# Will this change to a Trainium2 kernel pass its check?

The kernel runs 3 model parts in a row (bertb, ebf, cerebras) on the 8 cores of one Trainium2 chip. It is written with Tile and Bass and kept as a source tree under src/, which a build step joins into one file. The check builds it, runs it in the instruction-level simulator with the race detector on, and compares the outputs with a reference. The source before the change passes.

## The change

~~~diff
--- a/src/bertb/ffn.py
+++ b/src/bertb/ffn.py
@@ -1,11 +1,15 @@
-from src.bertb.config import D, EPS, LOC, TILES, WIDE
+from src.bertb.config import LOC, WIDE
 from src.bertb.plan import B_DOWN, B_O
-from src.common import norm, stream, transpose
-from src.common.mm import accumulate, halves, pair
-from src.common.types import ACT, ALU
+from src.common import stream
+from src.common.mm import accumulate, pair
+from src.common.types import ACT
 from src.common.vec import column
+COLS = (slice(0, 64), slice(64, WIDE))
 ORDER = (1, 0)
-COLS = {0: slice(0, 64), 1: slice(64, WIDE)}
+def halves(k, i, bank):
+    if i:
+        return [pair(k.arena, bank, 128)[:, b] for b in range(2)]
+    return [k.arena.bank(bank, 64, 384, row0=64 * b) for b in range(2)]
 def pads(k, n):
     k.nc.gpsimd.memset(k.t["rows1"][:], 0.0).then_inc(k.s.pool, 1)
     for name in ("recv", "x1T", "hidT"):
@@ -18,47 +22,23 @@
     nc.tensor.wait_ge(s.first["rows0"], 32)
     nc.tensor.wait_ge(s.att["mx"], 2 * 16)
     for i in ORDER:
-        m = (64, 128)[i]
-        for b in range(2):
-            ps = pair(k.arena, 2 * i, m)[:, b]
-            nc.tensor.matmul(ps, t["ident"][0 : TILES[i][1], 0:m], t["own"][0 : TILES[i][1], i, 384 * b : 384 * b + 384], start=True, stop=False)
-            nc.tensor.matmul(ps, t["ones"][:, 0:m], t["rows0"][:, B_O + 384 * b : B_O + 384 * b + 384], start=False, stop=False)
+        rows, m = ((64, 64), (120, 128))[i]
+        for b, ps in enumerate(halves(k, i, 2 * i)):
+            part = slice(384 * b, 384 * b + 384)
+            accumulate(nc, ps, [(t["ident"][0:rows, 0:m], t["own"][0:rows, i, part])], stop=False)
+            accumulate(nc, ps, [(t["ones"][:, 0:m], t["rows0"][:, B_O + 384 * b : B_O + 384 * b + 384])], start=False, stop=False)
     for w in wo:
         stream.arrived(nc.tensor, s, w)
     nc.tensor.wait_ge(s.rx["mix0a"], 16)
     nc.tensor.wait_ge(s.rx["mix0b"], 16)
     nc.tensor.wait_ge(s.pool, n.pool)
     for i in ORDER:
-        m = (64, 128)[i]
         for r in range(8):
-            for b in range(2):
-                op = nc.tensor.matmul(
-                    pair(k.arena, 2 * i, m)[:, b], t["recv"][:, r, COLS[i]], wo[r % 2].tensor[:, r // 2, 384 * b : 384 * b + 384], start=False, stop=r == 7
-                )
+            for b, ps in enumerate(halves(k, i, 2 * i)):
+                w = wo[r % 2].tensor[:, r // 2, 384 * b : 384 * b + 384]
+                op = accumulate(nc, ps, [(t["recv"][:, r, COLS[i]], w)], start=False, stop=r == 7)
         op.then_inc(s.pe, 1)
     return n._replace(pe=n.pe + 2)
-def norm_a(k, n):
-    nc, s, t = k.nc, k.s, k.t
-    gain = [t["vec"][:, column("bertb_g_a") + c : column("bertb_g_a") + c + 1] for c in range(6)]
-    bias = [t["vec"][:, column("bertb_b_a") + c : column("bertb_b_a") + c + 1] for c in range(6)]
-    for o, i in enumerate(ORDER):
-        m = TILES[i][1]
-        nc.vector.wait_ge(s.pe, n.pe - 1 + o)
-        norm.stats(nc, s, n.dve + 3 * o, n.pool + 3 * o, pair(k.arena, 2 * i, m), t["stat"], m, 16 * i, EPS, t["par"])
-    for o, i in enumerate(ORDER):
-        m = TILES[i][1]
-        nc.scalar.wait_ge(s.pool, n.pool + 3 * o + 3)
-        norm.normalize(nc, s, halves(t["zhat"][0:m, i, :]), pair(k.arena, 2 * i, m), t["stat"], m, 16 * i)
-    for o, i in enumerate(ORDER):
-        first, m = TILES[i]
-        outs = [t["x1T"][:, c, first : first + m] for c in range(6)]
-        nc.tensor.wait_ge(s.act, n.act + o + 1)
-        transpose.to_psum(nc, s, k.arena, t["zhat"][:, i, :], t["ident"], m, (4 + 2 * o, 5 + 2 * o))
-        nc.vector.wait_ge(s.pe, n.pe + 2 * o + 1)
-        transpose.out_dve(nc, s, k.arena, outs, gain, bias, m, 4 + 2 * o)
-        nc.scalar.wait_ge(s.pe, n.pe + 2 * o + 2)
-        transpose.out_act(nc, s, k.arena, outs, gain, bias, m, 5 + 2 * o)
-    return n._replace(dve=n.dve + 12, pool=n.pool + 6, act=n.act + 8, pe=n.pe + 4)
 def up(k, n):
     nc, s, t = k.nc, k.s, k.t
     nc.tensor.wait_ge(s.dve, n.dve)
@@ -78,38 +58,20 @@
     nc, s, t = k.nc, k.s, k.t
     for i in ORDER:
         m = (64, 128)[i]
-        for b in range(2):
-            ps = pair(k.arena, 4 + 2 * i, m)[:, b]
-            nc.tensor.matmul(ps, t["ones"][:, 0:m], t["rows0"][:, B_DOWN + 384 * b : B_DOWN + 384 * b + 384], start=True, stop=False)
+        for b, ps in enumerate(halves(k, i, 4 + 2 * i)):
+            bias = t["rows0"][:, B_DOWN + 384 * b : B_DOWN + 384 * b + 384]
+            accumulate(nc, ps, [(t["ones"][:, 0:m], bias)], stop=False)
             for c in range(3):
-                x1 = t["x1T"][:, 3 * b + c, COLS[i]]
-                nc.tensor.matmul(ps[:, 128 * c : 128 * c + 128], x1, t["ident"][:], start=False, stop=False)
+                accumulate(nc, ps[:, 128 * c : 128 * c + 128], [(t["x1T"][:, 3 * b + c, COLS[i]], t["ident"][:])], start=False, stop=False)
     for h in range(24):
         w = k.u[f"bertb_down{h // 6}"]
         if h % 6 == 0:
             stream.arrived(nc.tensor, s, w)
         nc.tensor.wait_ge(s.act, n.act + h + 1)
         for i in ORDER:
-            m = (64, 128)[i]
-            for b in range(2):
-                op = nc.tensor.matmul(
-                    pair(k.arena, 4 + 2 * i, m)[:, b], t["hidT"][:, h, COLS[i]], w.tensor[:, h % 6, 384 * b : 384 * b + 384], start=False, stop=h == 23
-                )
+            for b, ps in enumerate(halves(k, i, 4 + 2 * i)):
+                op = accumulate(nc, ps, [(t["hidT"][:, h, COLS[i]], w.tensor[:, h % 6, 384 * b : 384 * b + 384])], start=False, stop=h == 23)
             if h == 23 or (h % 6 == 5 and i == ORDER[1]):
                 op.then_inc(s.pe, 1)
     return n._replace(pe=n.pe + 29, act=n.act + 24)
-def norm_m(k, n, i, pe):
-    nc, s, t = k.nc, k.s, k.t
-    m = TILES[i][1]
-    col = lambda c: t["stat"][0:m, 16 * i + c : 16 * i + c + 1]
-    ps, tmp = pair(k.arena, 4 + 2 * i, m), t[f"tmp{i}"][0:m, :]
-    nc.vector.wait_ge(s.first["bcast"], 32)
-    nc.vector.wait_ge(s.pe, pe)
-    norm.stats(nc, s, n.dve, n.pool, ps, t["stat"], m, 16 * i, EPS, t["par"], shift=False)
-    nc.vector.wait_ge(s.dve, n.dve + 3)
-    nc.vector.scalar_tensor_tensor(halves(tmp), ps, col(norm.MEAN), halves(t["gm_bm"][0:m, 0, :]), ALU.subtract, ALU.mult).then_inc(s.dve, 1)
-    nc.vector.wait_ge(s.dve, n.dve + 4)
-    nc.vector.wait_ge(s.pool, n.pool + 2)
-    nc.vector.scalar_tensor_tensor(t["y0"][0:m, i, :], tmp, col(norm.RSTD), t["gm_bm"][0:m, 1, :], ALU.mult, ALU.add).then_inc(s.dve, 1)
-    return n._replace(dve=n.dve + 5, pool=n.pool + 2)
 
--- a/src/bertb/load.py
+++ b/src/bertb/load.py
@@ -1,14 +1,15 @@
 from concourse import bass
 from src.bertb.config import D, SEG0, SEGS, WIN
-from src.bertb.plan import B_DOWN, B_O
+from src.bertb.plan import B_DOWN, B_O, PE_OUT
 def first_act(k):
-    nc, s, rows = k.nc, k.s, k.t["rows0"]
-    nc.scalar.wait_ge(s.dve, 1)
     for i, name in enumerate("kqv"):
         w = k.ins[f"bertb_w_{name}"][:, :].rearrange("(k p) n -> p k n", p=128)
-        nc.scalar.dma_start(out=k.t["wkqv"][:, i], in_=w).then_inc(s.first[f"w{name}"], 16)
+        k.nc.scalar.dma_start(out=k.t["wkqv"][:, i], in_=w).then_inc(k.s.first[f"w{name}"], 16)
+def first_pool(k):
+    k.nc.gpsimd.wait_ge(k.s.dve, 1)
+    for i, name in enumerate("kqv"):
         b = bass.AP(k.ins[f"bertb_b_{name}"], 0, [[192, 1], [1, 192]])
-        nc.scalar.dma_start(out=rows[0:1, 192 * i : 192 * i + 192], in_=b).then_inc(s.first["row"], 16)
+        k.nc.gpsimd.dma_start(out=k.t["rows0"][0:1, 192 * i : 192 * i + 192], in_=b).then_inc(k.s.first["row"], 16)
 def first_sync(k):
     nc, s = k.nc, k.s
     tiles = k.ins["bertb_x"][:, :].rearrange("(t p) d -> p t d", p=128)
@@ -21,6 +22,13 @@
         nc.sync.dma_start(out=k.t["rows0"][0:1, col : col + D], in_=bass.AP(k.ins[name], 0, [[D, 1], [1, D]])).then_inc(s.first["rows0"], 16)
     for i, name in enumerate(("bertb_g_m", "bertb_b_m")):
         nc.sync.dma_start(out=k.t["gm_bm"][:, i, :], in_=bass.AP(k.ins[name], 0, [[0, 120], [1, D]])).then_inc(s.first["bcast"], 16)
+def late_sync(k):
+    nc, s = k.nc, k.s
+    nc.sync.wait_ge(s.pe, PE_OUT)
+    for i, name in enumerate(("bertb_g_m", "bertb_b_m")):
+        for b in range(2):
+            src = bass.AP(k.ins[name], 384 * b, [[0, 64], [1, 384]])
+            nc.sync.dma_start(out=k.t["gm_bm0"][64 * b : 64 * b + 64, i, :], in_=src).then_inc(s.first["bcast0"], 16)
 def own_sync(k, pid):
     nc, s, x, own, pad = k.nc, k.s, k.ins["bertb_x"], k.t["own"], k.dram["xpad"]
     last = SEG0 + 256 * (SEGS - 1) - 4
--- /dev/null
+++ b/src/bertb/norms.py
@@ -0,0 +1,79 @@
+from src.bertb.config import EPS
+from src.common import norm, transpose
+from src.common.mm import cols, halves, pair
+from src.common.types import ALU
+from src.common.vec import column
+def stats0(k, n, ps, shift):
+    nc, s, stat = k.nc, k.s, k.t["stat"]
+    nc.vector.bn_stats(out=stat[:, 0:6], in_=ps).then_inc(s.dve, 1)
+    nc.vector.wait_ge(s.dve, n.dve + 1)
+    nc.vector.tensor_copy(stat[0:64, 6:12], stat[64:128, 0:6]).then_inc(s.dve, 1)
+    nc.vector.wait_ge(s.dve, n.dve + 2)
+    two = stat[0:64, 0:12].rearrange("p (a b) -> p a b", a=2)
+    nc.vector.bn_aggr(out=stat[0:64, norm.MEAN : norm.VAR + 1], in_=two).then_inc(s.dve, 1)
+    norm.rstd(nc, s, n.dve + 3, n.pool, stat, 64, 0, EPS, k.t["par"])
+    if shift:
+        norm.shift_op(nc, s, n.pool + 2, stat, 64, 0)
+    nc.vector.wait_ge(s.pool, n.pool + 2 + shift)
+    last = norm.SHIFT if shift else norm.RSTD
+    nc.vector.tensor_copy(stat[64:128, norm.MEAN : last + 1], stat[0:64, norm.MEAN : last + 1]).then_inc(s.dve, 1)
+def norm_a(k, n):
+    nc, s, t = k.nc, k.s, k.t
+    gain, bias = cols(t["vec"], column("bertb_g_a"), 6), cols(t["vec"], column("bertb_b_a"), 6)
+    x1, x0 = pair(k.arena, 2, 120), k.arena.bank(0, 128, 384)
+    nc.vector.wait_ge(s.pe, n.pe - 1)
+    norm.stats(nc, s, n.dve, n.pool, x1, t["stat"], 120, 16, EPS, t["par"], shift=False)
+    norm.apply(nc, s, n.dve + 3, n.pool + 2, halves(t["zhat1"][:]), x1, t["stat"], 120, 16)
+    nc.vector.wait_ge(s.pe, n.pe)
+    stats0(k, n._replace(dve=n.dve + 4, pool=n.pool + 2), x0, True)
+    nc.scalar.wait_ge(s.dve, n.dve + 8)
+    norm.normalize(nc, s, t["zhat0"][:], x0, t["stat"], 128, 0)
+    nc.tensor.wait_ge(s.dve, n.dve + 4)
+    transpose.to_psum(nc, s, k.arena, t["zhat1"], t["ident"], 120, (4, 5))
+    outs = [t["x1T"][:, c, 64:184] for c in range(6)]
+    nc.vector.wait_ge(s.pe, n.pe + 1)
+    transpose.out_dve(nc, s, k.arena, outs, gain, bias, 120, 4)
+    nc.scalar.wait_ge(s.pe, n.pe + 2)
+    transpose.out_act(nc, s, k.arena, outs, gain, bias, 120, 5)
+    nc.tensor.wait_ge(s.act, n.act + 1)
+    for c in range(3):
+        op = nc.tensor.transpose(k.arena.bank16(6 + c // 2, 128, 128, 128 * (c % 2)), t["zhat0"][:, 128 * c : 128 * c + 128], t["ident"][:])
+        if c:
+            op.then_inc(s.pe, 1)
+    for b in range(2):
+        nc.vector.wait_ge(s.pe, n.pe + 3 + b)
+        for c in ((0, 1), (2,))[b]:
+            for half in range(2):
+                src = k.arena.bank16(6 + b, 128, 64, 128 * (c % 2) + 64 * half)
+                chunk = c + 3 * half
+                nc.vector.tensor_scalar(t["x1T"][:, chunk, 0:64], src, gain[chunk], bias[chunk], ALU.mult, ALU.add).then_inc(s.dve, 1)
+    return n._replace(dve=n.dve + 17, pool=n.pool + 5, act=n.act + 4, pe=n.pe + 4)
+def norm_m1(k, n, pe):
+    nc, s, t = k.nc, k.s, k.t
+    ps = pair(k.arena, 6, 120)
+    nc.vector.wait_ge(s.first["bcast"], 32)
+    nc.vector.wait_ge(s.pe, pe)
+    norm.stats(nc, s, n.dve, n.pool, ps, t["stat"], 120, 16, EPS, t["par"], shift=False)
+    nc.vector.wait_ge(s.dve, n.dve + 3)
+    scale(k, n._replace(dve=n.dve + 3, pool=n.pool + 2), halves(t["tmp1"][:]), ps, halves(t["gm_bm"][:, 0, :]), t["stat"][0:120, 16:32])
+    nc.vector.scalar_tensor_tensor(
+        t["y0b"][:], t["tmp1"][:], t["stat"][0:120, 16 + norm.RSTD : 17 + norm.RSTD], t["gm_bm"][:, 1, :], ALU.mult, ALU.add
+    ).then_inc(s.dve, 1)
+    return n._replace(dve=n.dve + 5, pool=n.pool + 2)
+def norm_m0(k, n, pe):
+    nc, s, t = k.nc, k.s, k.t
+    ps = k.arena.bank(4, 128, 384)
+    nc.vector.wait_ge(s.first["bcast0"], 64)
+    nc.vector.wait_ge(s.pe, pe)
+    stats0(k, n, ps, False)
+    nc.vector.wait_ge(s.dve, n.dve + 4)
+    scale(k, n._replace(dve=n.dve + 4, pool=n.pool + 2), t["tmp0"][:], ps, t["gm_bm0"][:, 0, :], t["stat"][:, 0:16])
+    rstd = t["stat"][:, norm.RSTD : norm.RSTD + 1]
+    nc.vector.scalar_tensor_tensor(t["y0a"][:], t["tmp0"][:], rstd, t["gm_bm0"][:, 1, :], ALU.mult, ALU.add).then_inc(s.dve, 1)
+    return n._replace(dve=n.dve + 6, pool=n.pool + 2)
+def scale(k, n, tmp, ps, gain, stat):
+    nc, s = k.nc, k.s
+    nc.vector.scalar_tensor_tensor(tmp, ps, stat[:, norm.MEAN : norm.MEAN + 1], gain, ALU.subtract, ALU.mult).then_inc(s.dve, 1)
+    nc.vector.wait_ge(s.dve, n.dve + 1)
+    nc.vector.wait_ge(s.pool, n.pool)
+
--- a/src/bertb/output.py
+++ b/src/bertb/output.py
@@ -1,11 +1,12 @@
 from src.common import exchange
-SENDS = 4
+SENDS = 5
 def send(k, n):
     k.nc.gpsimd.wait_ge(k.s.dve, n.dve)
-    y0, out = k.t["y0"], k.dram["y0"]
+    y0a, y0b, out = k.t["y0a"], k.t["y0b"], k.dram["y0"]
     for rank, to_rank0 in exchange.arms(k):
-        to_rank0(out[64 * rank : 64 * rank + 64, :], y0[0:64, 0, :], "out0")
+        for b in range(2):
+            to_rank0(out[64 * rank : 64 * rank + 64, 384 * b : 384 * b + 384], y0a[64 * b : 64 * b + 64, :], "out0")
         for g in range(3):
             row = 512 + 256 * g + 32 * rank
-            to_rank0(out[row : row + 32, :], y0[40 * g + 4 : 40 * g + 36, 1, :], "out0")
+            to_rank0(out[row : row + 32, :], y0b[40 * g + 4 : 40 * g + 36, :], "out0")
 
--- a/src/bertb/plan.py
+++ b/src/bertb/plan.py
@@ -21,7 +21,8 @@
         ("gm_bm", [120, 2, D], BF16, 70208),
         ("pm", [128, 8], F32, 73280),
         ("nm", [128, 16], BF16, 73312),
-        ("y0", [120, 2, D], BF16, 73568),
+        ("y0a", [128, 384], BF16, 73568),
+        ("y0b", [120, D], BF16, 75104),
     ]
     over_xs = [
         ("pt", [128, 4, 512], BF16, 0),
@@ -31,10 +32,12 @@
         ("kept", [64, 2, 480], F32, 11680),
     ]
     ffn = [
-        ("zhat", [120, 2, D], BF16, 15360),
+        ("zhat0", [128, 384], BF16, 15360),
+        ("zhat1", [120, D], BF16, 16896),
         ("x1T", [128, 6, WIDE], BF16, 18432),
         ("hidT", [128, 24, WIDE], BF16, 20736),
-        ("tmp0", [120, D], F32, 15360),
+        ("tmp0", [128, 384], F32, 15360),
+        ("gm_bm0", [128, 2, 384], BF16, 33024),
         ("tmp1", [120, D], F32, 29952),
     ]
     return A.table(arena, A.WORK, A.END, first + over_xs + ffn)
--- a/src/common/consts.py
+++ b/src/common/consts.py
@@ -18,7 +18,7 @@
         ],
     )
 def load_id(nc, s, t):
-    nc.sync.dma_start(out=t["pid"][:], in_=bass.AP(nc.partition_id_tensor, 0, [[0, 128], [1, 1]])).then_inc(s.first["pid"], 16)
+    nc.gpsimd.dma_start(out=t["pid"][:], in_=bass.AP(nc.partition_id_tensor, 0, [[0, 128], [1, 1]])).then_inc(s.first["pid"], 16)
 def emit(nc, s, n, t):
     nc.vector.memset(t["rows0"][:], 0.0).then_inc(s.dve, 1)
     nc.vector.memset(t["vec_rows"][:], 0.0).then_inc(s.dve, 1)
--- a/src/common/norm.py
+++ b/src/common/norm.py
@@ -9,15 +9,22 @@
     nc.vector.bn_aggr(out=stat[0:m, base + MEAN : base + VAR + 1], in_=st).then_inc(s.dve, 1)
     rstd(nc, s, dve + 3, pool, stat, m, base, eps, par)
     if shift:
-        col = lambda c: stat[0:m, base + c : base + c + 1]
-        nc.gpsimd.wait_ge(s.pool, pool + 2)
-        nc.gpsimd.tensor_scalar(col(SHIFT), col(MEAN), col(RSTD), -1.0, ALU.mult, ALU.mult).then_inc(s.pool, 1)
+        shift_op(nc, s, pool + 2, stat, m, base)
 def rstd(nc, s, dve, pool, stat, m, base, eps, par):
     col = lambda c: stat[0:m, base + c : base + c + 1]
     nc.gpsimd.wait_ge(s.dve, dve)
     nc.gpsimd.tensor_scalar(col(VAR), col(VAR), eps, None, ALU.add).then_inc(s.pool, 1)
     nc.gpsimd.wait_ge(s.pool, pool + 1)
     nc.gpsimd.tensor_tensor(col(RSTD), col(VAR), par[0:m, 4:5], ALU.pow).then_inc(s.pool, 1)
+def shift_op(nc, s, pool, stat, m, base):
+    col = lambda c: stat[0:m, base + c : base + c + 1]
+    nc.gpsimd.wait_ge(s.pool, pool)
+    nc.gpsimd.tensor_scalar(col(SHIFT), col(MEAN), col(RSTD), -1.0, ALU.mult, ALU.mult).then_inc(s.pool, 1)
+def apply(nc, s, dve, pool, out, x, stat, m, base):
+    col = lambda c: stat[0:m, base + c : base + c + 1]
+    nc.vector.wait_ge(s.dve, dve)
+    nc.vector.wait_ge(s.pool, pool)
+    nc.vector.tensor_scalar(out, x, col(MEAN), col(RSTD), ALU.subtract, ALU.mult).then_inc(s.dve, 1)
 def normalize(nc, s, out, x, stat, m, base):
     col = lambda c: stat[0:m, base + c : base + c + 1]
     nc.scalar.activation(out=out, in_=x, func=ACT.Identity, bias=col(SHIFT), scale=col(RSTD)).then_inc(s.act, 1)
--- a/src/common/sems.py
+++ b/src/common/sems.py
@@ -14,7 +14,7 @@
     done: object
 ATT = ("sc", "mx", "nm", "rw", "rc", "st", "ex", "av", "mv")
 RX = ("mix0a", "mix0b", "key0", "key1", "val0", "val1", "hand", "seg2", "mix2a", "mix2b", "row2a", "row2b", "sum2a", "sum2b", "out0", "out1", "out2a", "out2b")
-FIRST = ("pid", "wk", "wq", "wv", "x0", "x1", "x2", "x3", "x4", "vec", "row", "rows0", "xpad", "own", "bcast", "pbpad", "row1", "row2", "vec2", "xs2", "ebf_bias0", "ebf_bias1")
+FIRST = ("pid", "wk", "wq", "wv", "x0", "x1", "x2", "x3", "x4", "vec", "row", "rows0", "xpad", "own", "bcast", "bcast0", "pbpad", "row1", "row2", "vec2", "xs2", "ebf_bias0", "ebf_bias1")
 def alloc(tc):
     new = tc.alloc_semaphore
     return Sems(
--- a/src/ebf/gate.py
+++ b/src/ebf/gate.py
@@ -26,9 +26,7 @@
         nc.scalar.wait_ge(s.pe, n.pe + i + 1 + (i >= SUM_AT) + (i >= VAR_AT))
         dst = t["uT"][:, h - 12, :] if h >= 12 else t["aT"][:, h, :]
         nc.scalar.activation(out=dst, in_=ps, func=ACT.Gelu_apprx_tanh, bias=bias[h]).then_inc(s.act, 1)
-    nc.tensor.wait_ge(s.dve, n.dve + 5)
-    accumulate(nc, k.arena.bank(4, 128, LOC), [(t["ones_f"][0:LOC, :], t["diag_g"][:])]).then_inc(s.pe, 1)
-    return n._replace(pe=n.pe + 27, act=n.act + 24, dve=n.dve + 5, pool=n.pool + 1)
+    return n._replace(pe=n.pe + 26, act=n.act + 24, dve=n.dve + 5, pool=n.pool + 1)
 def sum_channels(k, n):
     k.nc.tensor.wait_ge(k.s.act, n.act + 12)
     ones = k.t["ones"][:, 0:128]
@@ -56,7 +54,9 @@
     nc.vector.tensor_scalar(t["diag_g"][:], t["ident"][0:LOC, 0:LOC], t["var_g"][:, 1:2], None, ALU.mult).then_inc(s.dve, 1)
 def scale(k, n):
     nc, s, t = k.nc, k.s, k.t
-    nc.vector.wait_ge(s.pe, n.pe)
+    nc.tensor.wait_ge(s.dve, n.dve)
+    accumulate(nc, k.arena.bank(4, 128, LOC), [(t["ones_f"][0:LOC, :], t["diag_g"][:])]).then_inc(s.pe, 1)
+    nc.vector.wait_ge(s.pe, n.pe + 1)
     nc.vector.tensor_tensor(t["cT"][:], t["cT"][:], everywhere(k.arena.bank(4, 128, LOC)), ALU.mult).then_inc(s.dve, 1)
     gain, bias = cols(t["vec"], column("ebf_g_s"), 12), cols(t["vec"], column("ebf_b_s"), 12)
     nc.vector.wait_ge(s.dve, n.dve + 1)
@@ -69,5 +69,5 @@
     nc.vector.wait_ge(s.act, n.act + 5)
     for side, edge in ((2, slice(0, 4)), (3, slice(LOC - 4, LOC))):
         nc.vector.tensor_scalar(t["uT"][:, :, edge], t["uT"][:, :, edge], t["par"][:, side : side + 1], None, ALU.mult).then_inc(s.dve, 1)
-    return n._replace(dve=n.dve + 10, act=n.act + 5)
+    return n._replace(pe=n.pe + 1, dve=n.dve + 10, act=n.act + 5)
 
--- a/src/ebf/hand.py
+++ b/src/ebf/hand.py
@@ -10,16 +10,15 @@
     exchange.gather(k, k.dram["y1_all"][:, :], x, "seg2", "R p f -> S (R p) f")
     nc.vector.wait_ge(s.dve, n.dve)
     nc.vector.wait_ge(s.act, n.act)
-    norm.stats(nc, s, n.dve, n.pool, halves(x), t["stat"], m, 0, EPS, t["par"])
-    nc.scalar.wait_ge(s.pool, n.pool + 3)
-    norm.normalize(nc, s, t["xhat3"][:], x, t["stat"], m, 0)
-    nc.tensor.wait_ge(s.act, n.act + 1)
+    norm.stats(nc, s, n.dve, n.pool, halves(x), t["stat"], m, 0, EPS, t["par"], shift=False)
+    norm.apply(nc, s, n.dve + 3, n.pool + 2, t["xhat3"][:], x, t["stat"], m, 0)
+    nc.tensor.wait_ge(s.dve, n.dve + 4)
     for c in range(6):
         op = nc.tensor.transpose(k.arena.bank16(0, 128, m, m * c), t["xhat3"][:, 128 * c : 128 * c + 128], t["ident"][0:m, 0:m])
     op.then_inc(s.pe, 1)
     nc.vector.wait_ge(s.pe, n.pe + 1)
     nc.vector.tensor_copy(t["hand_own"][:].rearrange("p c q -> p (c q)"), k.arena.bank16(0, 128, 6 * m)).then_inc(s.dve, 1)
-    nc.gpsimd.wait_ge(s.dve, n.dve + 4)
+    nc.gpsimd.wait_ge(s.dve, n.dve + 5)
     exchange.gather(k, t["hand_all"][:].rearrange("p r c q -> p r (c q)"), t["hand_own"][:].rearrange("p c q -> p (c q)"), "hand", "R p f -> S p R f")
-    return n._replace(dve=n.dve + 4, pool=n.pool + 3, act=n.act + 1, pe=n.pe + 1)
+    return n._replace(dve=n.dve + 5, pool=n.pool + 2, pe=n.pe + 1)
 
--- a/src/ebf/merge.py
+++ b/src/ebf/merge.py
@@ -45,7 +45,7 @@
     for b in range(2):
         ps = pair(k.arena, 4, 128)[:, b]
         part = slice(384 * b, 384 * b + 384)
-        accumulate(nc, ps, [(t["sel"][:], t["y0"][0:LOC, 1, part])], stop=False)
+        accumulate(nc, ps, [(t["sel"][:], t["y0b"][:, part])], stop=False)
         accumulate(nc, ps, [(t["ones"][:, 0:128], t["rows1"][:, B_MERGE + 384 * b : B_MERGE + 384 * b + 384])], start=False, stop=False)
     for g in range(3):
         for c in range(4 * g, 4 * g + 4):
--- a/src/ebf/mlp.py
+++ b/src/ebf/mlp.py
@@ -8,11 +8,11 @@
     nc, s, t = k.nc, k.s, k.t
     x = pair(k.arena, 4, OWN)
     nc.vector.wait_ge(s.pe, n.pe)
-    norm.stats(nc, s, n.dve, n.pool, x, t["stat"], OWN, 0, EPS, t["par"])
-    nc.scalar.wait_ge(s.pool, n.pool + 3)
-    norm.normalize(nc, s, halves(t["xhat2"][:]), x, t["stat"], OWN, 0)
+    norm.stats(nc, s, n.dve, n.pool, x, t["stat"], OWN, 0, EPS, t["par"], shift=False)
+    norm.apply(nc, s, n.dve + 3, n.pool + 2, halves(t["xhat2"][:]), x, t["stat"], OWN, 0)
+    nc.scalar.wait_ge(s.dve, n.dve + 4)
     nc.scalar.copy(halves(t["x2"][:]), x).then_inc(s.act, 1)
-    nc.tensor.wait_ge(s.act, n.act + 1)
+    nc.tensor.wait_ge(s.dve, n.dve + 4)
     transpose.to_psum(nc, s, k.arena, t["xhat2"], t["ident"], OWN, (0, 1))
     outs = [t["h2T"][:, c, :] for c in range(6)]
     gain, bias = cols(t["vec"], column("ebf_g_m"), 6), cols(t["vec"], column("ebf_b_m"), 6)
@@ -20,7 +20,7 @@
     transpose.out_dve(nc, s, k.arena, outs, gain, bias, OWN, 0)
     nc.scalar.wait_ge(s.pe, n.pe + 2)
     transpose.out_act(nc, s, k.arena, outs, gain, bias, OWN, 1)
-    return n._replace(dve=n.dve + 6, pool=n.pool + 3, act=n.act + 5, pe=n.pe + 2)
+    return n._replace(dve=n.dve + 7, pool=n.pool + 2, act=n.act + 4, pe=n.pe + 2)
 def up(k, n):
     nc, s, t = k.nc, k.s, k.t
     bias = cols(t["vec"], column("ebf_b_mup"), 12)
--- a/src/ebf/norm_in.py
+++ b/src/ebf/norm_in.py
@@ -4,12 +4,11 @@
 from src.ebf.config import EPS, LOC
 def emit(k, n):
     nc, s, t = k.nc, k.s, k.t
-    x = t["y0"][0:LOC, 1, :]
+    x = t["y0b"][:]
     nc.vector.wait_ge(s.dve, n.dve)
-    norm.stats(nc, s, n.dve, n.pool, halves(x), t["stat"], LOC, 16, EPS, t["par"])
-    nc.scalar.wait_ge(s.pool, n.pool + 3)
-    norm.normalize(nc, s, t["xhat"][:], x, t["stat"], LOC, 16)
-    nc.tensor.wait_ge(s.act, n.act + 1)
+    norm.stats(nc, s, n.dve, n.pool, halves(x), t["stat"], LOC, 16, EPS, t["par"], shift=False)
+    norm.apply(nc, s, n.dve + 3, n.pool + 2, t["xhat"][:], x, t["stat"], LOC, 16)
+    nc.tensor.wait_ge(s.dve, n.dve + 4)
     transpose.to_psum(nc, s, k.arena, t["xhat"], t["ident"], LOC, (0, 1))
     nc.vector.wait_ge(s.pe, n.pe + 1)
     nc.scalar.wait_ge(s.pe, n.pe + 2)
@@ -18,5 +17,5 @@
         gain, bias = cols(t["vec"], column(g), 6), cols(t["vec"], column(b), 6)
         transpose.out_dve(nc, s, k.arena, outs, gain, bias, LOC, 0)
         transpose.out_act(nc, s, k.arena, outs, gain, bias, LOC, 1)
-    return n._replace(dve=n.dve + 9, pool=n.pool + 3, act=n.act + 7, pe=n.pe + 2)
+    return n._replace(dve=n.dve + 10, pool=n.pool + 2, act=n.act + 6, pe=n.pe + 2)
 
--- a/src/ebf/plan.py
+++ b/src/ebf/plan.py
@@ -8,8 +8,9 @@
 PE_KEYS = PE_NORM + 2
 PE_VALUES = PE_KEYS + 6
 PE_GATE = PE_VALUES + 2
-PE_QUERIES = PE_GATE + 27
-PE_ATTEND = PE_QUERIES + 6
+PE_QUERIES = PE_GATE + 26
+PE_SCALE = PE_QUERIES + 6
+PE_ATTEND = PE_SCALE + 1
 PE_PROJECT = PE_ATTEND + 7
 PE_MERGE = PE_PROJECT + 8
 PE_NORM_M = PE_MERGE + 4
@@ -70,7 +71,7 @@
     ]
     for b, done in ((2, 6), (3, 12), (0, 19), (1, 26)):
         out.append(Unit(f"ebf_in{b}", [128, 6, D], by_chunks(w("in", D * b, D * b + D), 3), PE_GATE + done))
-    out.append(Unit("ebf_q", [128, 6, D], by_chunks(w("q", 0, D), 3), PE_ATTEND))
+    out.append(Unit("ebf_q", [128, 6, D], by_chunks(w("q", 0, D), 3), PE_SCALE))
     for b in range(2):
         window = lambda q: bass.AP(pbpad, pid * -32 + (736 - 256 * (2 - q) + 6 * b * PB), [[1, 40], [PB, 6], [1, D]])
         parts = [(slice(40 * q, 40 * q + 40), window(q)) for q in range(3)]
--- a/src/schedule.py
+++ b/src/schedule.py
@@ -1,5 +1,5 @@
 from contextlib import ExitStack
-from src.bertb import attend, ffn, load, output, project
+from src.bertb import attend, ffn, load, norms, output, project
 from src.bertb import plan as bertb_plan
 from src.cerebras import attend as cer_attend
 from src.cerebras import load as cer_load
@@ -43,6 +43,7 @@
     load.first_act(k)
     load.first_sync(k)
     n = consts.emit(nc, s, n, t)
+    load.first_pool(k)
     load.rows_sync(k)
     load.own_sync(k, pid)
     vec.load(nc, s, k.ins, t["vec_rows"])
@@ -58,27 +59,28 @@
     n = attend.send_a(k, n)
     attend.send_b(k)
     n = ffn.pads(k, n)
+    load.late_sync(k)
     ebf_load.rows(k, n.pool)
     n = taps.merge(k, n)
     n = ffn.project(k, n)
     stream.load(nc, s, [u for u in k.u.values() if bertb_plan.PE_OUT < u.after <= ebf_plan.PE_ATTEND])
-    n = ffn.norm_a(k, n)
+    n = norms.norm_a(k, n)
     before_up = n
     ffn.up(k, n)
     n = ffn.down(k, before_up)
-    n = ffn.norm_m(k, n, 1, bertb_plan.PE_END - 1)
+    n = norms.norm_m1(k, n, bertb_plan.PE_END - 1)
     return taps.select(k, n)
 def ebf(k, n, pid):
     n = norm_in.emit(k, n)
     n = ebf_project.keys(k, n)
     n = ebf_project.values(k, n)
     ebf_project.send(k, n)
-    n = ffn.norm_m(k, n, 0, bertb_plan.PE_END)
+    n = norms.norm_m0(k, n, bertb_plan.PE_END)
     output.send(k, n)
     n = gate.up(k, n)
+    n = ebf_project.queries(k, n)
     n = gate.scale(k, n)
     n = taps.late_pads(k, n)
-    n = ebf_project.queries(k, n)
     n = ebf_attend.emit(k, n)
     n = cer_load.zero(k, n)
     cer_load.rows(k, n, pid)
~~~

## Review

The diff moves tiles in the table of src/bertb/plan.py: tmp0 becomes 128 by 384, gm_bm0 is placed at 33024, zhat1 at 16896, y0a and y0b replace y0. Which tiles of that table share bytes with them, and what are the counts PE_OUT and PE_END?

~~~text
$ cat -n src/bertb/plan.py | sed -n '1,75p'
1	from concourse import bass
2	from src.bertb.config import D, HALF, LOC, T, WIDE
3	from src.common import arena as A
4	from src.common.stream import Unit, by_chunks
5	from src.common.types import BF16, F32
6	PAD = T + 8
7	def tensors(arena):
8	    first = [
9	        ("xs", [128, 10, D], BF16, 0),
10	        ("xT", [128, 6, PAD], BF16, 15360),
11	        ("wkqv", [128, 3, 6, 192], BF16, 30816),
12	        ("ka", [128, T], BF16, 42336),
13	        ("kb", [128, T], BF16, 44896),
14	        ("qa", [128, T], BF16, 47456),
15	        ("qbn", [64, PAD], BF16, 50016),
16	        ("qb", [128, 8 * HALF], BF16, 52608),
17	        ("vab", [128, 10, 2, 128], BF16, 54080),
18	        ("recv", [128, 8, WIDE], BF16, 59200),
19	        ("rows0", [128, 2112], BF16, 62272),
20	        ("own", [120, 2, D], BF16, 67136),
21	        ("gm_bm", [120, 2, D], BF16, 70208),
22	        ("pm", [128, 8], F32, 73280),
23	        ("nm", [128, 16], BF16, 73312),
24	        ("y0", [120, 2, D], BF16, 73568),
25	    ]
26	    over_xs = [
27	        ("pt", [128, 4, 512], BF16, 0),
28	        ("mixa", [64, PAD], BF16, 4096),
29	        ("send", [128, 8, LOC], BF16, 6688),
30	        ("rinv", [64, 512], F32, 9632),
31	        ("kept", [64, 2, 480], F32, 11680),
32	    ]
33	    ffn = [
34	        ("zhat", [120, 2, D], BF16, 15360),
35	        ("x1T", [128, 6, WIDE], BF16, 18432),
36	        ("hidT", [128, 24, WIDE], BF16, 20736),
37	        ("tmp0", [120, D], F32, 15360),
38	        ("tmp1", [120, D], F32, 29952),
39	    ]
40	    return A.table(arena, A.WORK, A.END, first + over_xs + ffn)
41	PE_PROJECT, PE_VEC, PE_ATTEND, PE_OUT, PE_NORM, PE_UP, PE_DOWN, PE_END = 0, 16, 19, 22, 24, 28, 52, 57
42	ATT = {"sc": 32, "mx": 32, "nm": 16, "rw": 16, "rc": 5, "st": 50, "ex": 50, "av": 50, "mv": 5}
43	B_KQV, B_O, B_DOWN = 0, 576, 1344
44	def units(ins):
45	    wo, up, down = ins["bertb_w_o"], ins["bertb_w_up"], ins["bertb_w_down"]
46	    lo, hi = slice(0, 64), slice(64, 128)
47	    out = []
48	    for h in range(2):
49	        a = bass.AP(wo, 128 * h * D, [[D, 64], [192 * D, 4], [1, D]])
50	        b = bass.AP(wo, 64 * D, [[D, 64], [192 * D, 4], [1, D]])
51	        out.append(Unit(f"bertb_wo{h}", [128, 4, D], [(lo, a), (hi, b)], PE_NORM))
52	    for b in range(4):
53	        src = up[:, 768 * b : 768 * b + 768].rearrange("(k p) n -> p k n", p=128)
54	        out.append(Unit(f"bertb_up{b}", [128, 6, 768], by_chunks(src, 3), PE_UP + 6 * b + 6))
55	    for b in range(4):
56	        src = down[768 * b : 768 * b + 768, :].rearrange("(k p) n -> p k n", p=128)
57	        out.append(Unit(f"bertb_down{b}", [128, 6, D], by_chunks(src, 3), PE_DOWN + b + 1 + b // 3))
58	    return out
~~~

Lines 34 to 38 place tmp1 at 29952 with 3072 bytes, so it ends at 33024, where gm_bm0 (2 x 384 x 2 = 1536) would begin, inside wkqv at 30816. Which further tables place tiles, and which lines name wkqv, PE_OUT, y0, zhat or gm_bm?

~~~text
$ grep -rnE 'wkqv|PE_OUT|A\.table\(|"y0"|"zhat|gm_bm|"tmp0"|"rows0"|"stat",|\[\"y0|"row"|"pid"' src
src/ebf/norm_in.py:7:    x = t["y0"][0:LOC, 1, :]
src/ebf/merge.py:48:        accumulate(nc, ps, [(t["sel"][:], t["y0"][0:LOC, 1, part])], stop=False)
src/ebf/plan.py:23:    diagonals = A.table(arena, A.DIAG, A.WORK, [("dg7", [128, 12, 7, 128], BF16, 0), ("dg3", [128, 12, 3, 128], BF16, 21504)])
src/ebf/plan.py:24:    return diagonals | A.table(
src/schedule.py:26:        shapes = {"y0": [1280, 768], "y1": [768, 768], "y1_all": [256, 768], "xpad": [264, 768], "pbpad": [12, ebf_plan.PB]}
src/schedule.py:31:        done = {(k.s.done, 1): [dram["y0"][:]], (k.s.done, 2): [dram["y1"][:]], (k.s.done, 3): [t["y2_all0"][:]]}
src/schedule.py:51:    stream.load(nc, s, [u for u in k.u.values() if u.after <= bertb_plan.PE_OUT])
src/schedule.py:64:    stream.load(nc, s, [u for u in k.u.values() if bertb_plan.PE_OUT < u.after <= ebf_plan.PE_ATTEND])
src/common/consts.py:5:    return A.table(
src/common/consts.py:14:            ("pid", [128, 1], U32, 3872),
src/common/consts.py:17:            ("stat", [128, 32], F32, 3968),
src/common/consts.py:21:    nc.sync.dma_start(out=t["pid"][:], in_=bass.AP(nc.partition_id_tensor, 0, [[0, 128], [1, 1]])).then_inc(s.first["pid"], 16)
src/common/consts.py:23:    nc.vector.memset(t["rows0"][:], 0.0).then_inc(s.dve, 1)
src/common/consts.py:35:    nc.vector.wait_ge(s.first["pid"], 16)
src/common/consts.py:36:    nc.vector.tensor_copy(pid_f[:], t["pid"][:]).then_inc(s.dve, 1)
src/common/consts.py:37:    nc.vector.tensor_scalar(t["bit"][:], t["pid"][:], 1, None, ALU.bitwise_and).then_inc(s.dve, 1)
src/common/sems.py:17:FIRST = ("pid", "wk", "wq", "wv", "x0", "x1", "x2", "x3", "x4", "vec", "row", "rows0", "xpad", "own", "bcast", "pbpad", "row1", "row2", "vec2", "xs2", "ebf_bias0", "ebf_bias1")
src/cerebras/plan.py:9:PE_OUT = PE_ATTEND + 9
src/cerebras/plan.py:10:PE_NORM = PE_OUT + 2
src/cerebras/plan.py:17:    return A.table(
src/bertb/output.py:5:    y0, out = k.t["y0"], k.dram["y0"]
src/bertb/project.py:22:    rows = k.t["rows0"][0:1, B_KQV : B_KQV + 576].rearrange("p (i c) -> p i c", i=3)
src/bertb/project.py:23:    nc.vector.wait_ge(s.first["row"], 48)
src/bertb/project.py:25:    for i, (w, p) in enumerate([(rows, 1)] + [(k.t["wkqv"][:, i], 128) for i in range(3)]):
src/bertb/project.py:64:        accumulate(nc, ps, [(t["wkqv"][:, j, i, 0:128], t["xT"][:, i, lo : lo + size]) for i in range(6)], stop=False)
src/bertb/project.py:65:        bias = t["rows0"][:, B_KQV + 192 * j : B_KQV + 192 * j + 128]
src/bertb/project.py:89:        accumulate(nc, ps, [(t["xT"][:, j, lo + 128 * i : lo + 128 * i + 128], t["wkqv"][:, 2, j, 0:128]) for j in range(6)], stop=False)
src/bertb/project.py:90:        op = accumulate(nc, ps, [(t["ones"][:, 0:128], t["rows0"][:, B_KQV + 384 : B_KQV + 512])], start=False)
src/bertb/plan.py:11:        ("wkqv", [128, 3, 6, 192], BF16, 30816),
src/bertb/plan.py:19:        ("rows0", [128, 2112], BF16, 62272),
src/bertb/plan.py:21:        ("gm_bm", [120, 2, D], BF16, 70208),
src/bertb/plan.py:24:        ("y0", [120, 2, D], BF16, 73568),
src/bertb/plan.py:34:        ("zhat", [120, 2, D], BF16, 15360),
src/bertb/plan.py:37:        ("tmp0", [120, D], F32, 15360),
src/bertb/plan.py:40:    return A.table(arena, A.WORK, A.END, first + over_xs + ffn)
src/bertb/plan.py:41:PE_PROJECT, PE_VEC, PE_ATTEND, PE_OUT, PE_NORM, PE_UP, PE_DOWN, PE_END = 0, 16, 19, 22, 24, 28, 52, 57
src/bertb/ffn.py:18:    nc.tensor.wait_ge(s.first["rows0"], 32)
src/bertb/ffn.py:25:            nc.tensor.matmul(ps, t["ones"][:, 0:m], t["rows0"][:, B_O + 384 * b : B_O + 384 * b + 384], start=False, stop=False)
src/bertb/ffn.py:51:        norm.normalize(nc, s, halves(t["zhat"][0:m, i, :]), pair(k.arena, 2 * i, m), t["stat"], m, 16 * i)
src/bertb/ffn.py:56:        transpose.to_psum(nc, s, k.arena, t["zhat"][:, i, :], t["ident"], m, (4 + 2 * o, 5 + 2 * o))
(48 lines in all)
~~~

Lines 25, 64 and 89 of src/bertb/project.py touch wkqv, and src/ebf/plan.py:24 opens a second table. Taken from those grep hits: which engine makes the last access of wkqv, and which pe count closes it?

~~~text
$ cat -n src/bertb/project.py | sed -n '14,93p'
14	    for head in range(2):
15	        nc.gpsimd.memset(t["vab"][:, :, head, HEAD:], 1.0).then_inc(s.pool, 1)
16	    nc.gpsimd.wait_ge(s.pool, n.pool + 6)
17	    for name in ("ka", "kb"):
18	        nc.gpsimd.memset(t[name][64:65, :], 1.0).then_inc(s.pool, 1)
19	    return n._replace(pool=n.pool + 8)
20	def select(k, n):
21	    nc, s, par = k.nc, k.s, k.t["par"]
22	    rows = k.t["rows0"][0:1, B_KQV : B_KQV + 576].rearrange("p (i c) -> p i c", i=3)
23	    nc.vector.wait_ge(s.first["row"], 48)
24	    nc.vector.wait_ge(s.dve, n.dve)
25	    for i, (w, p) in enumerate([(rows, 1)] + [(k.t["wkqv"][:, i], 128) for i in range(3)]):
26	        if i:
27	            nc.vector.wait_ge(s.first["w" + "kqv"[i - 1]], 16)
28	        nc.vector.tensor_scalar(w[:, :, 0:64], w[:, :, 0:64], par[0:p, 1:2], None, ALU.mult).then_inc(s.dve, 1)
29	        nc.vector.wait_ge(s.dve, n.dve + 2 * i + 1)
30	        nc.vector.scalar_tensor_tensor(w[:, :, 0:64], w[:, :, 128:192], par[0:p, 0:1], w[:, :, 0:64], ALU.mult, ALU.add).then_inc(s.dve, 1)
31	def transposes(k, n, lo, hi):
32	    nc, s, t = k.nc, k.s, k.t
33	    for i in range(lo, hi):
34	        bank = i % 4
35	        nc.tensor.wait_ge(s.first[f"x{i // 2}"], 16)
36	        if i >= 4:
37	            nc.tensor.wait_ge(s.act if i % 2 else s.dve, (n.act if i % 2 else n.dve) + evacs(i - 4))
38	        for c in range(6):
39	            op = nc.tensor.transpose(k.arena.bank16(bank, 128, 128, 128 * c), t["xs"][:, i, 128 * c : 128 * c + 128], t["ident"][:])
40	        op.then_inc(s.pe, 1)
41	        src = k.arena.bank16(bank, 128, 768).rearrange("p (c q) -> p c q", c=6)
42	        dst = t["xT"][:, :, 128 * i : 128 * i + 128]
43	        pe = n.pe + i + 2 * (i // 4) + 1
44	        if i % 2:
45	            nc.scalar.wait_ge(s.pe, pe)
46	            nc.scalar.copy(dst, src).then_inc(s.act, 1)
47	        else:
48	            nc.vector.wait_ge(s.pe, pe)
49	            nc.vector.tensor_copy(dst, src).then_inc(s.dve, 1)
50	def evacs(i):
51	    return i // 2 + 1 + 2 * (i // 4) + (SELECT if i % 2 == 0 and i >= 4 else 0)
52	def chunk(k, n, c):
53	    nc, s, t = k.nc, k.s, k.t
54	    lo, size = CHUNKS[c]
55	    done = min(4 * c + 4, 10)
56	    for j in range(2):
57	        g = 2 * c + j
58	        if c == 0:
59	            nc.tensor.wait_ge(s.dve, n.dve + 2 + 4 + 2 * j)
60	        if j == 0:
61	            nc.tensor.wait_ge(s.act, n.act + done // 2 + g)
62	            nc.tensor.wait_ge(s.dve, n.dve + done // 2 + g + (SELECT if c else 0))
63	        ps = k.arena.bank(4 + g % 4, 128, size)
64	        accumulate(nc, ps, [(t["wkqv"][:, j, i, 0:128], t["xT"][:, i, lo : lo + size]) for i in range(6)], stop=False)
65	        bias = t["rows0"][:, B_KQV + 192 * j : B_KQV + 192 * j + 128]
66	        accumulate(nc, ps, [(bias, t["ones"][:, 0:size])], start=False).then_inc(s.pe, 1)
67	        nc.vector.wait_ge(s.pe, n.pe + done + g + 1)
68	        nc.scalar.wait_ge(s.pe, n.pe + done + g + 1)
69	        a, b = (t["ka"], t["kb"]) if j == 0 else (t["qa"], t["qbn"])
70	        scale = 0.125 if j else 1.0
71	        nc.vector.tensor_scalar(a[0:64, lo : lo + size], ps[0:64], scale, None, ALU.mult).then_inc(s.dve, 1)
72	        nc.scalar.activation(out=b[0:64, lo : lo + size], in_=ps[64:128], func=ACT.Copy, scale=scale).then_inc(s.act, 1)
73	def emit(k, n):
74	    k.nc.tensor.wait_ge(k.s.pool, 4)
75	    for c in range(3):
76	        transposes(k, n, 4 * c, min(4 * c + 4, 10))
77	        if c == 0:
78	            select(k, n._replace(dve=n.dve + 2))
79	        chunk(k, n, c)
80	    return n._replace(pe=n.pe + 16, act=n.act + 11, dve=n.dve + 11 + SELECT)
81	def values(k, n, c):
82	    nc, s, t = k.nc, k.s, k.t
83	    lo, size = CHUNKS[c]
84	    tiles = size // 128
85	    if c == 2:
86	        nc.tensor.wait_ge(s.act, n.act + 1)
87	    for i in range(tiles):
88	        ps = k.arena.bank(4 + c % 2, 128, 128, 128 * i)
89	        accumulate(nc, ps, [(t["xT"][:, j, lo + 128 * i : lo + 128 * i + 128], t["wkqv"][:, 2, j, 0:128]) for j in range(6)], stop=False)
90	        op = accumulate(nc, ps, [(t["ones"][:, 0:128], t["rows0"][:, B_KQV + 384 : B_KQV + 512])], start=False)
91	    op.then_inc(s.pe, 1)
92	    nc.scalar.wait_ge(s.pe, n.pe + c + 1)
93	    v = k.arena.bank(4 + c % 2, 128, size).rearrange("p (i h c) -> p i h c", i=tiles, h=2)
~~~

Which tiles of the second table, opened at src/ebf/plan.py:24, lie over 33024 to 34560, and what are the counts around PE_GATE?

~~~text
$ cat -n src/ebf/plan.py | sed -n '1,80p'
1	from concourse import bass
2	from src.bertb import plan as before
3	from src.common import arena as A
4	from src.common.stream import Unit, by_chunks
5	from src.common.types import BF16, F32
6	from src.ebf.config import D, LOC, MID, OWN
7	PE_NORM = before.PE_END
8	PE_KEYS = PE_NORM + 2
9	PE_VALUES = PE_KEYS + 6
10	PE_GATE = PE_VALUES + 2
11	PE_QUERIES = PE_GATE + 27
12	PE_ATTEND = PE_QUERIES + 6
13	PE_PROJECT = PE_ATTEND + 7
14	PE_MERGE = PE_PROJECT + 8
15	PE_NORM_M = PE_MERGE + 4
16	PE_UP = PE_NORM_M + 2
17	PE_DOWN = PE_UP + 12
18	PE_HAND = PE_DOWN + 1
19	PE_END = PE_HAND + 1
20	B_V, B_MERGE, B_DOWN = 0, 768, 1536
21	PB = 1552
22	def tensors(arena):
23	    diagonals = A.table(arena, A.DIAG, A.WORK, [("dg7", [128, 12, 7, 128], BF16, 0), ("dg3", [128, 12, 3, 128], BF16, 21504)])
24	    return diagonals | A.table(
25	        arena, A.WORK, A.END,
26	        [
27	            ("rows1", [128, 2304], BF16, 0),
28	            ("mixn", [128, D], BF16, 4608),
29	            ("mixT1", [128, 6, LOC], BF16, 6144),
30	            ("aT", [128, 12, LOC], BF16, 9632),
31	            ("uT", [128, 12, LOC], BF16, 12512),
32	            ("cT", [128, 12, LOC], BF16, 15392),
33	            ("sq", [128, 12, LOC], BF16, 18272),
34	            ("mean_g", [128, LOC], F32, 21152),
35	            ("var_g", [LOC, 2], F32, 21632),
36	            ("diag_g", [LOC, LOC], F32, 27840),
37	            ("gated", [128, 12, MID], BF16, 22112),
38	            ("pairT", [128, 12, MID], BF16, 24576),
39	            ("mT", [128, 12, 128], BF16, 15392),
40	            ("ones_f", [128, 128], F32, 27328),
41	            ("prob", [128, 2, D], BF16, 29344),
42	            ("probT", [128, 2, 6, 128], BF16, 32416),
43	            ("key_all", [128, 8, 6, OWN], BF16, 35648),
44	            ("value_all", [128, 6, D], BF16, 44864),
45	            ("xhat", [LOC, D], BF16, 54080),
46	            ("haT", [128, 6, LOC], BF16, 55616),
47	            ("hgT", [128, 6, LOC], BF16, 57056),
48	            ("key_own", [128, 6, OWN], BF16, 58496),
49	            ("value_own", [OWN, D], BF16, 59648),
50	            ("qT", [128, 6, 128], BF16, 61184),
51	            ("x2", [OWN, D], BF16, 65792),
52	            ("xhat2", [OWN, D], BF16, 67328),
53	            ("h2T", [128, 6, OWN], BF16, 68864),
54	            ("hid1T", [128, 12, 128], BF16, 18464),
55	            ("y1", [OWN, D], BF16, 61184),
56	            ("hand_all", [128, 8, 6, 32], BF16, 62720),
57	            ("max_sum", [LOC, 24], F32, 28320),
58	            ("sel", [LOC, 128], BF16, 27040),
59	            ("ha_own", [128, 6, 128], BF16, 68672),
60	            ("xhat3", [32, D], BF16, 54080),
61	            ("hand_own", [128, 6, 32], BF16, 58496),
62	        ],
63	    )
64	def units(ins, pbpad, pid):
65	    w = lambda name, c0, c1: ins[f"ebf_w_{name}"][:, c0:c1].rearrange("(k p) n -> p k n", p=128)
66	    rows = lambda name, r0, r1: ins[f"ebf_w_{name}"][r0:r1, :].rearrange("(k p) n -> p k n", p=128)
67	    out = [
68	        Unit("ebf_k", [128, 6, D], by_chunks(w("k", 0, D), 3), PE_VALUES),
69	        Unit("ebf_v", [128, 6, D], by_chunks(w("v", 0, D), 3), PE_GATE),
70	    ]
71	    for b, done in ((2, 6), (3, 12), (0, 19), (1, 26)):
72	        out.append(Unit(f"ebf_in{b}", [128, 6, D], by_chunks(w("in", D * b, D * b + D), 3), PE_GATE + done))
73	    out.append(Unit("ebf_q", [128, 6, D], by_chunks(w("q", 0, D), 3), PE_ATTEND))
74	    for b in range(2):
75	        window = lambda q: bass.AP(pbpad, pid * -32 + (736 - 256 * (2 - q) + 6 * b * PB), [[1, 40], [PB, 6], [1, D]])
76	        parts = [(slice(40 * q, 40 * q + 40), window(q)) for q in range(3)]
77	        out.append(Unit(f"ebf_bias{b}", [LOC, 6, D], parts[0:2], PE_ATTEND + 2 + 4 * b, parts[2]))
78	    for b in range(2):
79	        out.append(Unit(f"ebf_out{b}", [128, 6, D], by_chunks(rows("out", D * b, D * b + D), 3), PE_PROJECT))
80	    out.append(Unit("ebf_o", [128, 6, D], by_chunks(w("o", 0, D), 3), PE_MERGE))
~~~

The wkqv accesses after select are PE reads, the last ones in values, and probT (32416 to 35488) lies over gm_bm0. Open are PE_OUT, bank 0 rows 64 to 128 now opened by project, probT, bank 4, the out0 counts and the pool queue. From the wait on att mx in the diff: what does attend do with values?

~~~text
$ cat -n src/bertb/attend.py | sed -n '62,141p'
62	        nc.scalar.wait_ge(att["av"], e - RING + 1)
63	    nc.scalar.activation(out=k.t["pt"][:, e % RING, 0:nq], in_=k.arena.bank(4 + e % 2, 128, nq), func=ACT.Exp).then_inc(att["ex"], 1)
64	def product(k, c, i):
65	    nc, att = k.nc, k.s.att
66	    head, _, nq = CHUNKS[c]
67	    e = N_KEY * c + i
68	    values, exps = k.t["vab"][:, i, "ab".index(head), :], k.t["pt"][:, e % RING, 0:nq]
69	    accumulate(
70	        nc, k.arena.bank(mix_bank(c), 128, nq), [(values, exps)], start=i == 0, stop=i == N_KEY - 1, after=(att["ex"], e + 1)
71	    ).then_inc(att["av"], 1)
72	def inverse(k, n, c):
73	    nc, s, att, t = k.nc, k.s, k.s.att, k.t
74	    nq = CHUNKS[c][2]
75	    nc.scalar.wait_ge(att["av"], N_KEY * (c + 1))
76	    if c:
77	        nc.scalar.wait_ge(att["mv"], c)
78	    nc.scalar.activation(out=t["rinv"][:, 0:nq], in_=k.arena.bank(mix_bank(c), 64, nq, row0=64), func=ACT.Ln).then_inc(s.act, 1)
79	    nc.scalar.wait_ge(s.act, n.act + 2 * c + 1)
80	    nc.scalar.activation(out=t["rinv"][:, 0:nq], in_=t["rinv"][:, 0:nq], func=ACT.Exp, scale=-1.0).then_inc(s.act, 1)
81	def mix(k, n, c):
82	    nc, s, att, t = k.nc, k.s, k.s.att, k.t
83	    head, q0, nq = CHUNKS[c]
84	    num, rinv = k.arena.bank(mix_bank(c), 64, nq), t["rinv"][:, 0:nq]
85	    nc.vector.wait_ge(s.act, n.act + 2 * c + 2)
86	    if head == "a":
87	        nc.vector.tensor_tensor(t["mixa"][:, q0 : q0 + nq], num, rinv, ALU.mult).then_inc(att["mv"], 1)
88	        return
89	    dve = n.dve + 2 * (c - 3)
90	    for half in range(2):
91	        nc.vector.tensor_scalar(t["kept"][:, half, 0:nq], rinv, t["par"][0:64, 1 - half : 2 - half], None, ALU.mult).then_inc(s.dve, 1)
92	    for half in range(2):
93	        nc.vector.wait_ge(s.dve, dve + 1 + half)
94	        out = t["send"][64:128]
95	        if q0 == 0:
96	            out, by = out[:, :, 32 * half : 32 * half + 32], lambda ap: ap.rearrange("p (r q) -> p r q", r=8)
97	        else:
98	            out = out[:, :, 64:].rearrange("p r (g q) -> p g r q", g=3)[:, :, :, 20 * half : 20 * half + 20]
99	            by = lambda ap: ap.rearrange("p (g r q) -> p g r q", g=3, r=8)
100	        op = nc.vector.tensor_tensor(out, by(num), by(t["kept"][:, half, 0:nq]), ALU.mult)
101	    op.then_inc(att["mv"], 1)
102	HALVES = [(c, u, half) for c in range(len(CHUNKS)) for u in range(len(units(c))) for half in range(2)]
103	EARLY = 8
104	def step(j):
105	    return (j - EARLY) * 27 // 20 if j < 28 else 2 * j - 28
106	def ahead(c, i):
107	    out = [(score, *HALVES[j]) for j in range(EARLY, len(HALVES)) if step(j) == N_KEY * c + i]
108	    if i >= 8 and c + 1 < len(CHUNKS):
109	        u = len(units(c + 1))
110	        out += [(turn, c + 1, j) for j in range(u) if (j == u - 1) == (i == 9)]
111	    return out
112	def run(k, item):
113	    item[0](k, *item[1:])
114	    if item[0] is score and item[3] == 1:
115	        negate(k, *item[1:3])
116	def emit(k, n):
117	    nc, s = k.nc, k.s
118	    nc.tensor.wait_ge(s.act, n.act)
119	    nc.tensor.wait_ge(s.dve, n.dve)
120	    nc.tensor.wait_ge(s.pool, 12)
121	    nc.scalar.preload_act_table_set("natural_log_exp_and_others")
122	    nc.scalar.wait_ge(s.pe, n.pe)
123	    nc.vector.wait_ge(s.pe, n.pe)
124	    nc.vector.memset(k.t["mixa"][:, T:], 0.0)
125	    for c in range(3):
126	        for half in HALVES[2 * c : 2 * c + 2]:
127	            run(k, (score, *half))
128	        project.values(k, n, c)
129	    turn(k, 0, 0)
130	    turn(k, 0, 1)
131	    row_copy(k, 0)
132	    for half in HALVES[6:EARLY]:
133	        run(k, (score, *half))
134	    nc.tensor.wait_ge(s.act, n.act + 3)
135	    n = n._replace(pe=n.pe + 3, act=n.act + 3)
136	    for c in range(len(CHUNKS)):
137	        turned(k, c, 0)
138	        turned(k, c, 1)
139	        for i in range(N_KEY):
140	            exponential(k, c, i)
141	            if i == 1 and c:
~~~

Lines 125 to 128 and 135 put the three values increments at the end of the count 22, after all wkqv matmuls in PE order, so the PE_OUT wait of late_sync follows them. Bank 0 was not shown. From mix_bank, turn and score here: which banks do they use, and what does att mx count against the readers of bank 0?

~~~text
$ cat -n src/bertb/attend.py | sed -n '8,62p'
8	N_KEY = T // 128
9	N_UNIT = sum(-(-q // 128) for _, _, q in CHUNKS)
10	RING = 4
11	def units(c):
12	    _, q0, nq = CHUNKS[c]
13	    return [(q0 + u, min(128, nq - u)) for u in range(0, nq, 128)]
14	def unit0(c):
15	    return sum(len(units(i)) for i in range(c))
16	def mix_bank(c):
17	    return 7 - c % 2
18	def score(k, c, u, half):
19	    nc, att = k.nc, k.s.att
20	    head, (q, m) = CHUNKS[c][0], units(c)[u]
21	    j = 2 * (unit0(c) + u) + half
22	    banks = k.arena.bank(2 * (j % 2), m, 1024).rearrange("p (b x) -> p b x", b=2)
23	    for b in range(2):
24	        key = 640 * half + 320 * b
25	        after = (att["mx"], j - 1) if j >= 2 and b == 0 else None
26	        op = accumulate(nc, banks[:, b, 0:320], [(k.t[f"q{head}"][:, q : q + m], k.t[f"k{head}"][:, key : key + 320])], after=after)
27	    op.then_inc(att["sc"], 1)
28	    nc.vector.wait_ge(att["sc"], j + 1)
29	    nc.vector.tensor_reduce(k.t["pm"][0:m, j % 8 : j % 8 + 1], banks[:, :, 0:320], AX.XY, ALU.max).then_inc(att["mx"], 1)
30	def negate(k, c, u):
31	    nc, att = k.nc, k.s.att
32	    m, g = units(c)[u][1], unit0(c) + u
33	    nc.vector.wait_ge(att["mx"], 2 * g + 2)
34	    if g >= 8:
35	        nc.vector.wait_ge(att["rw"], g - 7)
36	    nc.vector.tensor_reduce(k.t["nm"][0:m, g % 8 : g % 8 + 1], k.t["pm"][0:m, 2 * g % 8 : 2 * g % 8 + 2], AX.X, ALU.max, negate=True).then_inc(att["nm"], 1)
37	def turn(k, c, u):
38	    nc, att = k.nc, k.s.att
39	    m, g = units(c)[u][1], unit0(c) + u
40	    nc.tensor.wait_ge(att["nm"], g + 1)
41	    if u == 0 and c >= 2:
42	        nc.tensor.wait_ge(att["mv"], c - 1)
43	    row = k.arena.bank(mix_bank(c), 1, m, 128 * u, row0=64)
44	    nc.tensor.matmul(row, k.t["nm"][0:m, g % 8 : g % 8 + 1], k.t["ident"][0:m, 0:m], start=True, stop=True).then_inc(att["rw"], 1)
45	def row_copy(k, c):
46	    head, q0, nq = CHUNKS[c]
47	    k.nc.scalar.wait_ge(k.s.att["rw"], unit0(c + 1))
48	    k.nc.scalar.copy(k.t[f"q{head}"][64:65, q0 : q0 + nq], k.arena.bank(mix_bank(c), 1, nq, row0=64)).then_inc(k.s.att["rc"], 1)
49	def turned(k, c, i):
50	    nc, att = k.nc, k.s.att
51	    head, q0, nq = CHUNKS[c]
52	    e = N_KEY * c + i
53	    if i == 0:
54	        nc.tensor.wait_ge(att["rc"], c + 1)
55	    keys, queries = k.t[f"k{head}"][:, 128 * i : 128 * i + 128], k.t[f"q{head}"][:, q0 : q0 + nq]
56	    accumulate(nc, k.arena.bank(4 + e % 2, 128, nq), [(keys, queries)], after=(att["ex"], e - 1) if e >= 2 else None).then_inc(att["st"], 1)
57	def exponential(k, c, i):
58	    nc, att = k.nc, k.s.att
59	    nq, e = CHUNKS[c][2], N_KEY * c + i
60	    nc.scalar.wait_ge(att["st"], e + 1)
61	    if e >= RING:
62	        nc.scalar.wait_ge(att["av"], e - RING + 1)
~~~

Score lines 22 to 29 put banks 0 to 3 under DVE reduces counted by att mx, so the wait of 32 in project covers all of bank 0. Open: bank 4 rows 64 to 128 until norm_m0, and the move of queries before scale. Which banks, counts and tiles do keys, values and queries of ebf_project use?

~~~text
$ cat -n src/ebf/project.py | sed -n '1,70p'
1	from src.common import exchange, stream
2	from src.common.mm import accumulate, cols, pair
3	from src.common.types import ACT, ALU
4	from src.common.vec import column
5	from src.ebf.config import D, LOC, OWN, own
6	from src.ebf.plan import B_V
7	def keys(k, n):
8	    nc, s, t = k.nc, k.s, k.t
9	    w = k.u["ebf_k"]
10	    stream.arrived(nc.tensor, s, w)
11	    nc.tensor.wait_ge(s.dve, n.dve - 3)
12	    nc.tensor.wait_ge(s.act, n.act - 3)
13	    bias = cols(t["vec"], column("ebf_b_k"), 6)
14	    for m in range(6):
15	        free = (s.act if m % 2 else s.dve, (n.act if m % 2 else n.dve) + m // 2) if m >= 2 else None
16	        ps = k.arena.bank(2 + m % 2, 128, LOC)
17	        accumulate(nc, ps, [(w.tensor[:, c, 128 * m : 128 * m + 128], t["haT"][:, c, :]) for c in range(6)], after=free).then_inc(s.pe, 1)
18	        dst = t["key_own"][:, m, :].rearrange("p (g q) -> p g q", g=3)
19	        if m % 2:
20	            nc.scalar.wait_ge(s.pe, n.pe + m + 1)
21	            nc.scalar.activation(out=dst, in_=own(ps), func=ACT.Identity, bias=bias[m]).then_inc(s.act, 1)
22	        else:
23	            nc.vector.wait_ge(s.pe, n.pe + m + 1)
24	            nc.vector.tensor_scalar(dst, own(ps), bias[m], None, ALU.add).then_inc(s.dve, 1)
25	    return n._replace(pe=n.pe + 6, dve=n.dve + 3, act=n.act + 3)
26	def values(k, n):
27	    nc, s, t = k.nc, k.s, k.t
28	    w = k.u["ebf_v"]
29	    stream.arrived(nc.tensor, s, w)
30	    nc.tensor.wait_ge(s.first["row1"], 48)
31	    nc.vector.tensor_copy(t["ha_own"][:, :, 0:OWN].rearrange("p c (g q) -> p c g q", g=3), t["haT"][:].rearrange("p c (g q) -> p c g q", g=3)[:, :, :, 4:36]).then_inc(s.dve, 1)
32	    nc.tensor.wait_ge(s.dve, n.dve + 1)
33	    nc.tensor.wait_ge(s.pool, n.pool)
34	    for b in range(2):
35	        ps = pair(k.arena, 6, 128)[:, b]
36	        part = slice(384 * b, 384 * b + 384)
37	        accumulate(nc, ps, [(t["ones"][:, 0:128], t["rows1"][:, B_V + 384 * b : B_V + 384 * b + 384])], stop=False)
38	        accumulate(nc, ps, [(t["ha_own"][:, c, :], w.tensor[:, c, part]) for c in range(6)], start=False).then_inc(s.pe, 1)
39	    nc.vector.wait_ge(s.pe, n.pe + 1)
40	    nc.vector.tensor_copy(t["value_own"][:, 0:384], pair(k.arena, 6, OWN)[:, 0]).then_inc(s.dve, 1)
41	    nc.scalar.wait_ge(s.pe, n.pe + 2)
42	    nc.scalar.copy(t["value_own"][:, 384:], pair(k.arena, 6, OWN)[:, 1]).then_inc(s.act, 1)
43	    return n._replace(pe=n.pe + 2, dve=n.dve + 2, act=n.act + 1)
44	def send(k, n):
45	    nc, s, t = k.nc, k.s, k.t
46	    nc.gpsimd.wait_ge(s.tx, 32)
47	    for i in range(2):
48	        nc.gpsimd.wait_ge(s.dve, n.dve - 3 + i)
49	        nc.gpsimd.wait_ge(s.act, n.act - 3 + 2 * i)
50	        part = slice(3 * i, 3 * i + 3)
51	        to, mine = t["key_all"][:, :, part].rearrange("p r m q -> p r (m q)"), t["key_own"][:, part].rearrange("p m q -> p (m q)")
52	        exchange.gather(k, to, mine, f"key{i}", "R p f -> S p R f")
53	    nc.gpsimd.wait_ge(s.dve, n.dve)
54	    nc.gpsimd.wait_ge(s.act, n.act)
55	    for i in range(2):
56	        part = slice(384 * i, 384 * i + 384)
57	        exchange.gather(k, t["value_all"][:, :, part], t["value_own"][:, part], f"val{i}", "R (g i) f -> S (R i) g f", g=6)
58	def queries(k, n):
59	    nc, s, t = k.nc, k.s, k.t
60	    w = k.u["ebf_q"]
61	    stream.arrived(nc.tensor, s, w)
62	    bias = cols(t["vec"], column("ebf_b_q"), 6)
63	    for m in range(6):
64	        ps, free = k.arena.bank(6 + m % 2, 128, LOC), (s.act, n.act + m - 1) if m >= 2 else None
65	        accumulate(nc, ps, [(w.tensor[:, c, 128 * m : 128 * m + 128], t["haT"][:, c, :]) for c in range(6)], after=free).then_inc(s.pe, 1)
66	        nc.scalar.wait_ge(s.pe, n.pe + m + 1)
67	        nc.scalar.activation(out=t["qT"][:, m, 0:LOC], in_=ps, func=ACT.Identity, bias=bias[m], scale=0.125).then_inc(s.act, 1)
68	    return n._replace(pe=n.pe + 6, act=n.act + 6)
~~~

Keys use banks 2 and 3, values 6 and 7, so bank 4 is free of both. Line 64 gives queries no wait before the first write of banks 6 and 7, and queries now precedes the PE wait on s.dve that gate.up ended with. Which banks does gate read, with which engine, and what did that wait imply?

~~~text
$ cat -n src/ebf/gate.py | sed -n '1,74p'
1	from src.common import stream
2	from src.common.mm import accumulate, cols
3	from src.common.types import ACT, ALU
4	from src.common.vec import column
5	from src.ebf.config import CH, EPS, LOC
6	ORDER = tuple(range(12, 24)) + tuple(range(12))
7	SUM_AT, VAR_AT = 13, 20
8	def up(k, n):
9	    nc, s, t = k.nc, k.s, k.t
10	    bias = cols(t["vec"], column("ebf_b_in"), 24)
11	    for i, h in enumerate(ORDER):
12	        if i == SUM_AT:
13	            sum_channels(k, n)
14	            center(k, n)
15	        if i == VAR_AT:
16	            variance(k, n)
17	        w = k.u[f"ebf_in{h // 6}"]
18	        if h % 6 == 0:
19	            stream.arrived(nc.tensor, s, w)
20	        if i < 4:
21	            nc.tensor.wait_ge(s.dve, n.dve)
22	            nc.tensor.wait_ge(s.act, n.act)
23	        ps, free = k.arena.bank(i % 4, 128, LOC), (s.act, n.act + i - 3) if i >= 4 else None
24	        weights = lambda c: w.tensor[:, c, 128 * (h % 6) : 128 * (h % 6) + 128]
25	        accumulate(nc, ps, [(weights(c), t["hgT"][:, c, :]) for c in range(6)], after=free).then_inc(s.pe, 1)
26	        nc.scalar.wait_ge(s.pe, n.pe + i + 1 + (i >= SUM_AT) + (i >= VAR_AT))
27	        dst = t["uT"][:, h - 12, :] if h >= 12 else t["aT"][:, h, :]
28	        nc.scalar.activation(out=dst, in_=ps, func=ACT.Gelu_apprx_tanh, bias=bias[h]).then_inc(s.act, 1)
29	    nc.tensor.wait_ge(s.dve, n.dve + 5)
30	    accumulate(nc, k.arena.bank(4, 128, LOC), [(t["ones_f"][0:LOC, :], t["diag_g"][:])]).then_inc(s.pe, 1)
31	    return n._replace(pe=n.pe + 27, act=n.act + 24, dve=n.dve + 5, pool=n.pool + 1)
32	def sum_channels(k, n):
33	    k.nc.tensor.wait_ge(k.s.act, n.act + 12)
34	    ones = k.t["ones"][:, 0:128]
35	    accumulate(k.nc, k.arena.bank(4, 128, LOC), [(ones, k.t["uT"][:, c, :]) for c in range(12)]).then_inc(k.s.pe, 1)
36	def everywhere(stat):
37	    return stat.unsqueeze(1).broadcast_to([128, 12, LOC])
38	def center(k, n):
39	    nc, s, t = k.nc, k.s, k.t
40	    nc.vector.wait_ge(s.pe, n.pe + SUM_AT + 1)
41	    nc.vector.tensor_scalar(t["mean_g"][:], k.arena.bank(4, 128, LOC), 1.0 / CH, None, ALU.mult).then_inc(s.dve, 1)
42	    nc.vector.wait_ge(s.dve, n.dve + 1)
43	    nc.vector.tensor_tensor(t["cT"][:], t["uT"][:], everywhere(t["mean_g"][:]), ALU.subtract).then_inc(s.dve, 1)
44	    nc.vector.wait_ge(s.dve, n.dve + 2)
45	    nc.vector.tensor_tensor(t["sq"][:], t["cT"][:], t["cT"][:], ALU.mult).then_inc(s.dve, 1)
46	def variance(k, n):
47	    nc, s, t = k.nc, k.s, k.t
48	    nc.tensor.wait_ge(s.dve, n.dve + 3)
49	    var = k.arena.bank(5, LOC, 1)
50	    accumulate(nc, var, [(t["sq"][:, c, :], t["ones"][:, 0:1]) for c in range(12)]).then_inc(s.pe, 1)
51	    nc.vector.wait_ge(s.pe, n.pe + VAR_AT + 2)
52	    nc.vector.tensor_scalar(t["var_g"][:, 0:1], var, 1.0 / CH, EPS, ALU.mult, ALU.add).then_inc(s.dve, 1)
53	    nc.gpsimd.wait_ge(s.dve, n.dve + 4)
54	    nc.gpsimd.tensor_tensor(t["var_g"][:, 1:2], t["var_g"][:, 0:1], t["par"][0:LOC, 4:5], ALU.pow).then_inc(s.pool, 1)
55	    nc.vector.wait_ge(s.pool, n.pool + 1)
56	    nc.vector.tensor_scalar(t["diag_g"][:], t["ident"][0:LOC, 0:LOC], t["var_g"][:, 1:2], None, ALU.mult).then_inc(s.dve, 1)
57	def scale(k, n):
58	    nc, s, t = k.nc, k.s, k.t
59	    nc.vector.wait_ge(s.pe, n.pe)
60	    nc.vector.tensor_tensor(t["cT"][:], t["cT"][:], everywhere(k.arena.bank(4, 128, LOC)), ALU.mult).then_inc(s.dve, 1)
61	    gain, bias = cols(t["vec"], column("ebf_g_s"), 12), cols(t["vec"], column("ebf_b_s"), 12)
62	    nc.vector.wait_ge(s.dve, n.dve + 1)
63	    nc.scalar.wait_ge(s.dve, n.dve + 1)
64	    for c in range(7):
65	        nc.vector.tensor_scalar(t["uT"][:, c, :], t["cT"][:, c, :], gain[c], bias[c], ALU.mult, ALU.add).then_inc(s.dve, 1)
66	    for c in range(7, 12):
67	        nc.scalar.activation(out=t["uT"][:, c, :], in_=t["cT"][:, c, :], func=ACT.Identity, bias=bias[c], scale=gain[c]).then_inc(s.act, 1)
68	    nc.vector.wait_ge(s.dve, n.dve + 8)
69	    nc.vector.wait_ge(s.act, n.act + 5)
70	    for side, edge in ((2, slice(0, 4)), (3, slice(LOC - 4, LOC))):
71	        nc.vector.tensor_scalar(t["uT"][:, :, edge], t["uT"][:, :, edge], t["par"][:, side : side + 1], None, ALU.mult).then_inc(s.dve, 1)
72	    return n._replace(dve=n.dve + 10, act=n.act + 5)
~~~

Gate uses banks 0 to 5, and its waits at lines 21 and 22 cover the values reads of 6 and 7 as well as norm_m0 on bank 4; diag_g keeps the s.dve wait in scale. Following late_pads and SENDS in the diff: who writes probT, who waits on tx and counts SENDS, and where does src use gpsimd.dma_start?

~~~text
$ grep -rnE 'late_pads|SENDS|s\.tx|\["probT"\]|\["prob"\]|\["mT"\]|"tx"|\["qT"\]|\["x2"\]|gpsimd\.dma_start|"out0"|s\.first\["(pid|row)"\]' src
src/ebf/output.py:2:SENDS = 3
src/ebf/hand.py:7:    nc.gpsimd.wait_ge(s.tx, 96)
src/ebf/mlp.py:14:    nc.scalar.copy(halves(t["x2"][:]), x).then_inc(s.act, 1)
src/ebf/mlp.py:44:        accumulate(nc, ps, [(t["ident"][0:OWN, :], t["x2"][:, part])], stop=False)
src/ebf/project.py:46:    nc.gpsimd.wait_ge(s.tx, 32)
src/ebf/project.py:67:        nc.scalar.activation(out=t["qT"][:, m, 0:LOC], in_=ps, func=ACT.Identity, bias=bias[m], scale=0.125).then_inc(s.act, 1)
src/ebf/merge.py:55:        out = t["mT"][:, 4 * g : 4 * g + 4, 0:OWN]
src/ebf/merge.py:70:            op = accumulate(nc, pair(k.arena, 4, 128)[:, b], [(t["mT"][:, c, :], w[:, 384 * b : 384 * b + 384])], start=False, stop=c == 11)
src/ebf/taps.py:24:def late_pads(k, n):
src/ebf/attend.py:25:        op = accumulate(nc, ps[:, 256 * g : 256 * g + 256], [(rows_of(t["qT"], h)[:, h // 2, :], keys)], start=False, stop=g != 0)
src/ebf/attend.py:35:        out=t["prob"][0:LOC, h % 2, :], in_=k.arena.bank(2 * (h % 2), LOC, 768), func=ACT.Exp, bias=t["max_sum"][:, h : h + 1],
src/ebf/attend.py:45:        op = nc.tensor.transpose(k.arena.bank16(4 + h % 2, 128, 128, 128 * g), t["prob"][:, h % 2, 128 * g : 128 * g + 128], t["ident"][:])
src/ebf/attend.py:53:    dst, src = t["probT"][:, h % 2].rearrange("p g q -> p (g q)"), k.arena.bank16(4 + h % 2, 128, 768)
src/ebf/attend.py:65:    accumulate(nc, ps, [(t["probT"][:, h % 2, g, :], t["value_all"][:, g, HEAD * h : HEAD * h + HEAD]) for g in range(6)]).then_inc(att["av"], 1)
src/ebf/attend.py:69:    nc.vector.memset(t["prob"][96:128], 0.0).then_inc(s.dve, 1)
src/schedule.py:80:    n = taps.late_pads(k, n)
src/schedule.py:94:    exchange.collect(k, "out0", output.SENDS)
src/schedule.py:104:    exchange.collect(k, "out1", ebf_output.SENDS)
src/schedule.py:112:    exchange.leave(k, 14, output.SENDS + ebf_output.SENDS + 2)
src/common/consts.py:21:    nc.sync.dma_start(out=t["pid"][:], in_=bass.AP(nc.partition_id_tensor, 0, [[0, 128], [1, 1]])).then_inc(s.first["pid"], 16)
src/common/consts.py:35:    nc.vector.wait_ge(s.first["pid"], 16)
src/common/exchange.py:5:    k.nc.gpsimd.remote_dma_broadcast_einops(out, in_, remote_sem=k.s.rx[sem], local_sem=k.s.tx, rearrange=pattern)
src/common/exchange.py:7:    k.nc.gpsimd.remote_dma_broadcast_einops(out, in_, remote_sem=k.s.rx[sem], local_sem=k.s.tx, repeat=pattern, sizes=sizes or None)
src/common/exchange.py:27:    k.nc.gpsimd.wait_ge(k.s.tx, ARRIVED * broadcasts)
src/common/sems.py:16:RX = ("mix0a", "mix0b", "key0", "key1", "val0", "val1", "hand", "seg2", "mix2a", "mix2b", "row2a", "row2b", "sum2a", "sum2b", "out0", "out1", "out2a", "out2b")
src/common/sems.py:29:        tx=new("tx"),
src/bertb/output.py:2:SENDS = 4
src/bertb/output.py:7:        to_rank0(out[64 * rank : 64 * rank + 64, :], y0[0:64, 0, :], "out0")
src/bertb/output.py:10:            to_rank0(out[row : row + 32, :], y0[40 * g + 4 : 40 * g + 36, 1, :], "out0")
src/bertb/project.py:23:    nc.vector.wait_ge(s.first["row"], 48)
src/bertb/load.py:11:        nc.scalar.dma_start(out=rows[0:1, 192 * i : 192 * i + 192], in_=b).then_inc(s.first["row"], 16)
~~~

The grep put qT, prob and probT in src/ebf/attend.py lines 25 to 69, with late_pads in src/ebf/taps.py, and no gpsimd.dma_start in src. From those hits: what makes attend wait for qT, for scale on bank 4 and for norm_m0 before prob and probT are written?

~~~text
$ cat -n src/ebf/attend.py | sed -n '14,92p'
14	    free = (att["ex"], ATT["ex"] + h - 1) if h >= 2 else None
15	    ps = k.arena.bank(2 * (h % 2), 128, 768)
16	    for g in range(3):
17	        window = bias.tensor[:, h % 6, 256 * g : 256 * g + 256].rearrange("p (r a i) -> p a r i", r=8, a=2)
18	        op = accumulate(nc, ps[:, 256 * g : 256 * g + 256], [(t["flip"][0:LOC, :], window)], start=g != 1, stop=False, after=None if g else free)
19	    if h % 6 == 5:
20	        op.then_inc(s.pe, 1)
21	    if h in (0, 6):
22	        nc.tensor.wait_ge(s.rx[f"key{h // 6}"], 16)
23	    for g in range(3):
24	        keys = rows_of(t["key_all"], h)[:, :, h // 2, 32 * g : 32 * g + 32].rearrange("p r (a i) -> p a r i", a=2)
25	        op = accumulate(nc, ps[:, 256 * g : 256 * g + 256], [(rows_of(t["qT"], h)[:, h // 2, :], keys)], start=False, stop=g != 0)
26	    op.then_inc(att["sc"], 1)
27	    nc.vector.wait_ge(att["sc"], ATT["sc"] + h + 1)
28	    nc.vector.tensor_reduce(t["max_sum"][:, h : h + 1], ps[0:LOC], AX.X, ALU.max, negate=True).then_inc(att["nm"], 1)
29	def exponential(k, n, h):
30	    nc, att, t = k.nc, k.s.att, k.t
31	    nc.scalar.wait_ge(att["nm"], ATT["nm"] + h + 1)
32	    if h >= 2:
33	        nc.scalar.wait_ge(att["st"], ATT["st"] + h - 1)
34	    nc.scalar.activation(
35	        out=t["prob"][0:LOC, h % 2, :], in_=k.arena.bank(2 * (h % 2), LOC, 768), func=ACT.Exp, bias=t["max_sum"][:, h : h + 1],
36	        accum_out=t["max_sum"][:, 12 + h : 13 + h],
37	    ).then_inc(att["ex"], 1)
38	def turn(k, n, h):
39	    nc, att, t = k.nc, k.s.att, k.t
40	    copied = "rc" if h % 2 else "mx"
41	    nc.tensor.wait_ge(att["ex"], ATT["ex"] + h + 1)
42	    if h >= 2:
43	        nc.tensor.wait_ge(att[copied], ATT[copied] + h // 2)
44	    for g in range(6):
45	        op = nc.tensor.transpose(k.arena.bank16(4 + h % 2, 128, 128, 128 * g), t["prob"][:, h % 2, 128 * g : 128 * g + 128], t["ident"][:])
46	    op.then_inc(att["st"], 1)
47	def copy(k, n, h):
48	    engine = k.nc.scalar if h % 2 else k.nc.vector
49	    att, t = k.s.att, k.t
50	    engine.wait_ge(att["st"], ATT["st"] + h + 1)
51	    if h >= 2:
52	        engine.wait_ge(att["av"], ATT["av"] + h - 1)
53	    dst, src = t["probT"][:, h % 2].rearrange("p g q -> p (g q)"), k.arena.bank16(4 + h % 2, 128, 768)
54	    if h % 2:
55	        k.nc.scalar.copy(dst, src).then_inc(att["rc"], 1)
56	    else:
57	        k.nc.vector.tensor_copy(dst, src).then_inc(att["mx"], 1)
58	def product(k, n, h):
59	    nc, s, att, t = k.nc, k.s, k.s.att, k.t
60	    if h in (0, 6):
61	        nc.tensor.wait_ge(s.rx[f"val{h // 6}"], 16)
62	    copied = "rc" if h % 2 else "mx"
63	    nc.tensor.wait_ge(att[copied], ATT[copied] + h // 2 + 1)
64	    ps = k.arena.bank(6, 128, HEAD, HEAD * h)
65	    accumulate(nc, ps, [(t["probT"][:, h % 2, g, :], t["value_all"][:, g, HEAD * h : HEAD * h + HEAD]) for g in range(6)]).then_inc(att["av"], 1)
66	def emit(k, n):
67	    nc, s, att, t = k.nc, k.s, k.s.att, k.t
68	    nc.tensor.wait_ge(s.act, n.act)
69	    nc.vector.memset(t["prob"][96:128], 0.0).then_inc(s.dve, 1)
70	    nc.scalar.wait_ge(s.dve, n.dve + 1)
71	    nc.tensor.wait_ge(s.dve, n.dve + 1)
72	    score(k, n, 0)
73	    score(k, n, 1)
74	    exponential(k, n, 0)
75	    for h in range(HEADS):
76	        if h + 1 < HEADS:
77	            exponential(k, n, h + 1)
78	        if h + 2 < HEADS:
79	            score(k, n, h + 2)
80	        if h == 1:
81	            conv.taps(k, n.pe, n.dve + 1, 0, 7)
82	        elif h == 3:
83	            conv.taps(k, n.pe + 2, n.dve + 2, 1, 7)
84	        elif h == 5:
85	            conv.taps(k, n.pe + 3, n.dve + 3, 2, 7)
86	        elif h == 7:
87	            conv.project(k, n.pe + 4, n.dve + 4, 0, 7)
88	        turn(k, n, h)
89	        copy(k, n, h)
90	        if h == 8:
91	            nc.tensor.wait_ge(s.dve, n.dve + 7)
92	        if h:
~~~

Lines 68 to 71 make PE wait for the full n.act and n.dve + 1, and the exponentials' writes of prob, the writes of probT and those of bank 4 follow that; the memset of prob in line 69 comes before it, on DVE. Line 25 reads all 128 columns of qT, and late_pads now follows queries. From src/ebf/taps.py:24: what does late_pads write and wait for?

~~~text
$ cat -n src/ebf/taps.py | sed -n '1,62p'
1	from src.common.types import ALU
2	from src.common.vec import column
3	from src.ebf.config import LOC, OWN, own
4	def gate(k, n):
5	    k.nc.gpsimd.wait_ge(k.s.dve, n.dve)
6	    k.nc.gpsimd.wait_ge(k.s.pool, n.pool)
7	    b_q = k.t["vec"][:, column("ebf_b_q") : column("ebf_b_q") + 6]
8	    k.nc.gpsimd.tensor_scalar(b_q, b_q, 0.125, None, ALU.mult).then_inc(k.s.pool, 1)
9	    diagonals(k, "dg7", column("ebf_taps"), 7)
10	    return n._replace(pool=n.pool + 13)
11	def merge(k, n):
12	    mid = k.t["vec"][:, column("ebf_merge_taps") + 12 : column("ebf_merge_taps") + 24]
13	    k.nc.gpsimd.tensor_scalar(mid, mid, 1.0, None, ALU.add).then_inc(k.s.pool, 1)
14	    k.nc.gpsimd.wait_ge(k.s.pool, n.pool + 1)
15	    diagonals(k, "dg3", column("ebf_merge_taps"), 3)
16	    return n._replace(pool=n.pool + 13)
17	def select(k, n):
18	    k.nc.gpsimd.memset(k.t["ones_f"][:], 1.0).then_inc(k.s.pool, 1)
19	    for name, first in (("sel", OWN), ("ha_own", OWN), ("qT", LOC)):
20	        k.nc.gpsimd.memset(k.t[name][..., first:], 0.0).then_inc(k.s.pool, 1)
21	    k.nc.gpsimd.wait_ge(k.s.pool, n.pool + 4)
22	    k.nc.gpsimd.tensor_copy(k.t["sel"][:, 0:OWN].rearrange("p (g q) -> p g q", g=3), own(k.t["ident"][0:LOC, 0:LOC])).then_inc(k.s.pool, 1)
23	    return n._replace(pool=n.pool + 5)
24	def late_pads(k, n):
25	    k.nc.gpsimd.wait_ge(k.s.dve, n.dve)
26	    for name in ("mT", "hid1T"):
27	        k.nc.gpsimd.memset(k.t[name][:, :, OWN:], 0.0).then_inc(k.s.pool, 1)
28	    return n._replace(pool=n.pool + 2)
29	def diagonals(k, out, first, taps):
30	    t, shape = k.t, [128, taps, 128]
31	    for c in range(12):
32	        tap = t["vec"][:, first + c : first + c + 12 * (taps - 1) + 1 : 12]
33	        eye = t["ident"][:].unsqueeze(1).broadcast_to(shape)
34	        k.nc.gpsimd.tensor_tensor(t[out][:, c], eye, tap.unsqueeze(2).broadcast_to(shape), ALU.mult).then_inc(k.s.pool, 1)
~~~

Lines 24 to 28 show that late_pads pads mT and hid1T on gpsimd after n.dve, and lines 19 to 20 show that qT pads come from select with columns from LOC, so the new order overwrites no query. From SENDS and load_id in the diff: how are out0 sends counted, and what precedes the pid transfer on gpsimd?

~~~text
$ grep -rnE 'load_id|consts\.emit|rank0|ARRIVED|sends|first_(act|sync|pool)\(|taps\.gate|gpsimd\.(iota|affine_select|memset)|s\.done|def (arms|collect|leave)' src
src/ebf/output.py:6:    for rank, to_rank0 in exchange.arms(k):
src/ebf/output.py:9:            to_rank0(k.dram["y1"][row : row + 32, :], k.t["y1"][32 * g : 32 * g + 32, :], "out1")
src/ebf/taps.py:18:    k.nc.gpsimd.memset(k.t["ones_f"][:], 1.0).then_inc(k.s.pool, 1)
src/ebf/taps.py:20:        k.nc.gpsimd.memset(k.t[name][..., first:], 0.0).then_inc(k.s.pool, 1)
src/ebf/taps.py:27:        k.nc.gpsimd.memset(k.t[name][:, :, OWN:], 0.0).then_inc(k.s.pool, 1)
src/schedule.py:31:        done = {(k.s.done, 1): [dram["y0"][:]], (k.s.done, 2): [dram["y1"][:]], (k.s.done, 3): [t["y2_all0"][:]]}
src/schedule.py:33:        done[k.s.done, 4] = rest + [arena.psum[:]] + [dram[x][:] for x in ("y1_all", "xpad", "pbpad")]
src/schedule.py:42:    consts.load_id(nc, s, t)
src/schedule.py:43:    load.first_act(k)
src/schedule.py:44:    load.first_sync(k)
src/schedule.py:45:    n = consts.emit(nc, s, n, t)
src/schedule.py:56:    n = taps.gate(k, n)
src/common/consts.py:20:def load_id(nc, s, t):
src/common/consts.py:27:    nc.gpsimd.memset(t["ident"][:], 0.0).then_inc(s.pool, 1)
src/common/consts.py:28:    nc.gpsimd.memset(t["flip"][:], 0.0).then_inc(s.pool, 1)
src/common/consts.py:31:        nc.gpsimd.affine_select(
src/common/exchange.py:3:ARRIVED = 16
src/common/exchange.py:8:def arms(k):
src/common/exchange.py:19:def collect(k, sem, count):
src/common/exchange.py:23:    k.nc.gpsimd.nop().then_inc(k.s.done, 1)
src/common/exchange.py:24:def leave(k, broadcasts, sends):
src/common/exchange.py:26:        k.nc.gpsimd.wait_ge(k.s.sent, engines(arm.logical % N_CORE) * sends)
src/common/exchange.py:27:    k.nc.gpsimd.wait_ge(k.s.tx, ARRIVED * broadcasts)
src/cerebras/output.py:6:    for rank, to_rank0 in exchange.arms(k):
src/cerebras/output.py:7:        to_rank0(k.t[f"y2_all{i}"][:, COLS * rank : COLS * rank + COLS], k.t["y2"][:, i, :], "out2" + "ab"[i])
src/cerebras/load.py:14:    k.nc.gpsimd.memset(k.t["rows2"][:], 0.0).then_inc(k.s.pool, 1)
src/cerebras/load.py:25:    nc.gpsimd.memset(mask[:, 0:2, :], 0.0).then_inc(s.pool, 1)
src/cerebras/load.py:28:        nc.gpsimd.affine_select(
src/bertb/output.py:6:    for rank, to_rank0 in exchange.arms(k):
src/bertb/output.py:7:        to_rank0(out[64 * rank : 64 * rank + 64, :], y0[0:64, 0, :], "out0")
src/bertb/output.py:10:            to_rank0(out[row : row + 32, :], y0[40 * g + 4 : 40 * g + 36, 1, :], "out0")
src/bertb/project.py:12:        nc.gpsimd.memset(t[name][64:128, :], 0.0).then_inc(s.pool, 1)
src/bertb/project.py:15:        nc.gpsimd.memset(t["vab"][:, :, head, HEAD:], 1.0).then_inc(s.pool, 1)
src/bertb/project.py:18:        nc.gpsimd.memset(t[name][64:65, :], 1.0).then_inc(s.pool, 1)
src/bertb/ffn.py:10:    k.nc.gpsimd.memset(k.t["rows1"][:], 0.0).then_inc(k.s.pool, 1)
src/bertb/ffn.py:12:        k.nc.gpsimd.memset(k.t[name][:, :, LOC:], 0.0).then_inc(k.s.pool, 1)
src/bertb/load.py:4:def first_act(k):
src/bertb/load.py:12:def first_sync(k):
~~~

The grep showed leave counting direct sends on s.sent apart from tx, and load_id at src/schedule.py:42 ahead of consts.emit. It did not show every gpsimd wait in consts.emit, nor src/ebf/merge.py. Does the changed kernel pass?

## Verdict

1. The change splits the 64-row bertb half over 128 partitions, adds gm_bm0 at 33024, moves pid and row transfers to gpsimd, and puts queries before scale.
2. gm_bm0 ends at 34560 inside wkqv (30816). The last wkqv reads are values matmuls (bertb/project.py:89); attend.py:125-135 ends them at count 22 = PE_OUT, so late_sync follows. tmp1 ends at 33024; key_all starts at 35648. probT (32416) is written after attend.py:68-71 of ebf waits for n.dve.
3. Bank 0: att mx 32 covers the DVE score reduces. Bank 4: keys use 2 and 3, values 6 and 7, gate.up waits for n.dve before sum_channels.
4. The first two writes of queries to banks 6 and 7 have no wait of their own, but gate.py:21-22 already waited for the values copies. up gives 26 PE increments, queries 6, scale 1. The diag_g wait stays; late_pads writes mT and hid1T after n.dve, not qT.
5. stats0 gives 4 DVE increments, norm_a 17 and 5 on pool; the waits match.
6. Five sends enter collect and leave through SENDS; s.sent is apart from tx, so tx 96 in hand is likely untouched.
7. Open: what consts.emit puts on gpsimd ahead of the row transfers, the gpsimd transfers themselves, and banks 0 and 1 before mlp's transposes, which lost the ACT wait. Each is likely harmless.

Forecast: passes.

## The check

~~~text
tile_stack_bertb_ebf_cerebras.py: 42 modules, 1959 lines
Relative error of output 0 in the simulator: 3.541e-03
Relative error of output 1 in the simulator: 5.658e-03
Relative error of output 2 in the simulator: 6.332e-03
1 passed
~~~

## What the pass rests on

The changed kernel passed with relative errors from 3.5e-03 to 6.3e-03. The choice with most weight is likely the PE_OUT wait of late_sync, since gm_bm0 lies inside wkqv. From the calls around load.late_sync in the schedule: what stands ahead of it on the sync queue?

~~~text
$ cat -n src/schedule.py | sed -n '38,76p'
38	        store(tc, outs, dram, t)
39	def bertb(k, pid):
40	    nc, s, t = k.nc, k.s, k.t
41	    n = Counts()
42	    consts.load_id(nc, s, t)
43	    load.first_act(k)
44	    load.first_sync(k)
45	    n = consts.emit(nc, s, n, t)
46	    load.first_pool(k)
47	    load.rows_sync(k)
48	    load.own_sync(k, pid)
49	    vec.load(nc, s, k.ins, t["vec_rows"])
50	    cer_load.columns(k, pid)
51	    ebf_load.position_bias(k)
52	    stream.load(nc, s, [u for u in k.u.values() if u.after <= bertb_plan.PE_OUT])
53	    n = project.frames(k, n)
54	    n = project.emit(k, n)
55	    n = project.half_of_b(k, n)
56	    n = vec.transpose(nc, s, n, k.arena, t["vec_rows"], t["ident"], t["vec"], 0)
57	    n = taps.gate(k, n)
58	    n = attend.emit(k, n)
59	    n = attend.send_a(k, n)
60	    attend.send_b(k)
61	    n = ffn.pads(k, n)
62	    load.late_sync(k)
63	    ebf_load.rows(k, n.pool)
64	    n = taps.merge(k, n)
65	    n = ffn.project(k, n)
66	    stream.load(nc, s, [u for u in k.u.values() if bertb_plan.PE_OUT < u.after <= ebf_plan.PE_ATTEND])
67	    n = norms.norm_a(k, n)
68	    before_up = n
69	    ffn.up(k, n)
70	    n = ffn.down(k, before_up)
71	    n = norms.norm_m1(k, n, bertb_plan.PE_END - 1)
72	    return taps.select(k, n)
73	def ebf(k, n, pid):
74	    n = norm_in.emit(k, n)
75	    n = ebf_project.keys(k, n)
76	    n = ebf_project.values(k, n)
~~~

The order of late_sync among the loads is in the schedule. The body of late_sync in src/bertb/load.py is where the wait sits. What waits do rows_sync and own_sync put on the sync queue ahead of it?

~~~text
$ cat -n src/bertb/load.py | sed -n '1,60p'
1	from concourse import bass
2	from src.bertb.config import D, SEG0, SEGS, WIN
3	from src.bertb.plan import B_DOWN, B_O, PE_OUT
4	def first_act(k):
5	    for i, name in enumerate("kqv"):
6	        w = k.ins[f"bertb_w_{name}"][:, :].rearrange("(k p) n -> p k n", p=128)
7	        k.nc.scalar.dma_start(out=k.t["wkqv"][:, i], in_=w).then_inc(k.s.first[f"w{name}"], 16)
8	def first_pool(k):
9	    k.nc.gpsimd.wait_ge(k.s.dve, 1)
10	    for i, name in enumerate("kqv"):
11	        b = bass.AP(k.ins[f"bertb_b_{name}"], 0, [[192, 1], [1, 192]])
12	        k.nc.gpsimd.dma_start(out=k.t["rows0"][0:1, 192 * i : 192 * i + 192], in_=b).then_inc(k.s.first["row"], 16)
13	def first_sync(k):
14	    nc, s = k.nc, k.s
15	    tiles = k.ins["bertb_x"][:, :].rearrange("(t p) d -> p t d", p=128)
16	    for i in range(5):
17	        nc.sync.dma_start(out=k.t["xs"][:, 2 * i : 2 * i + 2, :], in_=tiles[:, 2 * i : 2 * i + 2, :]).then_inc(s.first[f"x{i}"], 16)
18	def rows_sync(k):
19	    nc, s = k.nc, k.s
20	    nc.sync.wait_ge(s.dve, 1)
21	    for col, name in ((B_O, "bertb_b_o"), (B_DOWN, "bertb_b_down")):
22	        nc.sync.dma_start(out=k.t["rows0"][0:1, col : col + D], in_=bass.AP(k.ins[name], 0, [[D, 1], [1, D]])).then_inc(s.first["rows0"], 16)
23	    for i, name in enumerate(("bertb_g_m", "bertb_b_m")):
24	        nc.sync.dma_start(out=k.t["gm_bm"][:, i, :], in_=bass.AP(k.ins[name], 0, [[0, 120], [1, D]])).then_inc(s.first["bcast"], 16)
25	def late_sync(k):
26	    nc, s = k.nc, k.s
27	    nc.sync.wait_ge(s.pe, PE_OUT)
28	    for i, name in enumerate(("bertb_g_m", "bertb_b_m")):
29	        for b in range(2):
30	            src = bass.AP(k.ins[name], 384 * b, [[0, 64], [1, 384]])
31	            nc.sync.dma_start(out=k.t["gm_bm0"][64 * b : 64 * b + 64, i, :], in_=src).then_inc(s.first["bcast0"], 16)
32	def own_sync(k, pid):
33	    nc, s, x, own, pad = k.nc, k.s, k.ins["bertb_x"], k.t["own"], k.dram["xpad"]
34	    last = SEG0 + 256 * (SEGS - 1) - 4
35	    nc.sync.dma_start(out=pad[0:260, :], in_=x[last : last + 260, :]).then_inc(s.first["xpad"], 16)
36	    nc.sync.dma_start(out=pad[260:264, :], in_=x[0:4, :]).then_inc(s.first["xpad"], 16)
37	    nc.sync.dma_start(out=own[0:64, 0, :], in_=x[bass.ds(pid * 64, 64), :]).then_inc(s.first["own"], 16)
38	    for g in range(2):
39	        nc.sync.dma_start(out=own[WIN * g : WIN * g + WIN, 1, :], in_=x[bass.ds(pid * 32 + (SEG0 + 256 * g - 4), WIN), :]).then_inc(s.first["own"], 16)
40	    nc.sync.wait_ge(s.first["xpad"], 32)
41	    nc.sync.dma_start(out=own[2 * WIN : 3 * WIN, 1, :], in_=pad[bass.ds(pid * 32, WIN), :]).then_inc(s.first["own"], 16)
~~~

Ahead of late_sync, rows_sync puts its s.dve wait and own_sync the xpad wait on sync, and line 27 alone in late_sync waits for PE. By bytes, gm_bm0 (33024 to 34560) meets the q part of wkqv (30816 + 2304 to 30816 + 4608) and the last 96 bytes of the k part before it, not the values part named in the verdict. Does the order against the last q group carry the pass?

The PE wait in late_sync keeps the gm_bm0 transfers behind the projection matmuls that read the same bytes as wkqv. The q weights lie at 33120 to 35424, and their last reader is chunk 2 with j = 1, count 10 + 5 + 1 = 16. A wait of 22 - 7 = 15 is met by the group with j = 0, so the transfer is no longer ordered after the q group.

~~~diff
--- a/src/bertb/load.py
+++ b/src/bertb/load.py
@@ -24,7 +24,7 @@
         nc.sync.dma_start(out=k.t["gm_bm"][:, i, :], in_=bass.AP(k.ins[name], 0, [[0, 120], [1, D]])).then_inc(s.first["bcast"], 16)
 def late_sync(k):
     nc, s = k.nc, k.s
-    nc.sync.wait_ge(s.pe, PE_OUT)
+    nc.sync.wait_ge(s.pe, PE_OUT - 7)
     for i, name in enumerate(("bertb_g_m", "bertb_b_m")):
         for b in range(2):
             src = bass.AP(k.ins[name], 384 * b, [[0, 64], [1, 384]])
~~~

Data race: the race detector likely raises RaceCondition on the bytes of wkqv and gm_bm0, between the sync transfer and the last q matmuls of the projection on PE.

~~~text
tile_stack_bertb_ebf_cerebras.py: 42 modules, 1959 lines
E   concourse.bass_interp.WorkerRaceCondition: Worker process crashed during simulation: 1 (exit code 1), 2 (exit code 1), 3 (exit code 1), 4 (exit code 1), 5 (exit code 1), 6 (exit code 1), 7 (exit code 1), 8 (exit code 1)
E   Worker 1 raised bass_rust.RaceCondition: Single-core race (core 0)
E   WRITE(timed_kernel/gm_bm0_131) without proper synchronization with prior op READ(timed_kernel/wkqv_106) which is PE instruction #96, but this WRITE is only synchronized with PE instructions through #95. The current op is SDMA packets on HWDGE queue of SP (qSPDynamicHW) engines 0,1,2,3,4,5,6,7,8,9,10,11,12,13,14,15 (#68 on engine 0).
E   Prior Instruction I-527 :  PE Matmult out=[dt.float32@psum_set+2560:[[4096, 128], [1, 256]]] in=[dt.bfloat16@timed_kernel/xT_105_set+1024:[[7728, 128], [1, 256]], dt.bfloat16@timed_kernel/wkqv_106_set+1152:[[3456, 128], [1, 128]]] start_tensor_calc=True stop_tensor_calc=False tile_size=(128, 128) tile_position=(0, 0)  layer=timed_kernel
E   Current Instruction I-1175 :  SP DMACopy wait:S[pe]>=15 out=[dt.bfloat16@timed_kernel/gm_bm0_131_set:[[768, 64], [1, 384]]] in=[dt.bfloat16@bertb_g_m_set:[[0, 64], [1, 384]]] queue=qSPDynamicHW mode=Copy oob_is_err=True cce_op=AluOpType.bypass single_packet=False ant_dge_precooked=False  update:S[first_bcast0]+=16 layer=timed_kernel
E   Prior READ AP: PhysicalAccessPattern(ap=[[3456, 128], [1, 128]], offset=1152, dtype=dt.bfloat16, dynamic_ap_info=None, memref='timed_kernel/wkqv_106', memsetref='timed_kernel/wkqv_106_set', shape_register=None, bass_ap=None)
E   Current WRITE AP: PhysicalAccessPattern(ap=[[768, 64], [1, 384]], offset=0, dtype=dt.bfloat16, dynamic_ap_info=None, memref='timed_kernel/gm_bm0_131', memsetref='timed_kernel/gm_bm0_131_set', shape_register=None, bass_ap=None)
E   Shadow view of prior READ:127
E   Shadow view of current WRITE:559
E   Prior Instruction Traceback:
E     File "test_sim_stack_bertb_ebf_cerebras.py", line 1161, in test_tile_stack_bertb_ebf_cerebras
E       _rtest()
E     File "test_sim_stack_bertb_ebf_cerebras.py", line 867, in test_tile_stack_bertb_ebf_cerebras
E       _ret = tile_stack_bertb_ebf_cerebras_kernel(tc, ins, outs)
E     File "src/main.py:15, in tile_stack_bertb_ebf_cerebras_kernel
E       schedule__run(tc, ins, outs)
E     File "src/schedule.py:35, in schedule__run
E       n = schedule__bertb(k, pid)
E     File "src/schedule.py:54, in schedule__bertb
E       n = bertb_project__emit(k, n)
E     File "src/bertb/project.py:79, in bertb_project__emit
E       bertb_project__chunk(k, n, c)
E     File "src/bertb/project.py:64, in bertb_project__chunk
E       common_mm__accumulate(nc, ps, [(t["wkqv"][:, j, i, 0:128], t["xT"][:, i, lo : lo + size]) for i in range(6)], stop=False)
E     File "src/common/mm.py:3, in common_mm__accumulate
E       op = nc.tensor.matmul(out, lhsT, rhs, start=start and i == 0, stop=stop and i == len(pairs) - 1)
E   Current Instruction Traceback:
E     File "test_sim_stack_bertb_ebf_cerebras.py", line 1161, in test_tile_stack_bertb_ebf_cerebras
E       _rtest()
E     File "test_sim_stack_bertb_ebf_cerebras.py", line 867, in test_tile_stack_bertb_ebf_cerebras
E       _ret = tile_stack_bertb_ebf_cerebras_kernel(tc, ins, outs)
E     File "src/main.py:15, in tile_stack_bertb_ebf_cerebras_kernel
E       schedule__run(tc, ins, outs)
E     File "src/schedule.py:35, in schedule__run
E       n = schedule__bertb(k, pid)
E     File "src/schedule.py:62, in schedule__bertb
E       bertb_load__late_sync(k)
E     File "src/bertb/load.py:31, in bertb_load__late_sync
E       nc.sync.dma_start(out=k.t["gm_bm0"][64 * b : 64 * b + 64, i, :], in_=src).then_inc(s.first["bcast0"], 16)
E   caused by RuntimeError: in instruction I-1175: OpDebugInfo(OpDebugInfoData { op_name: None, tensorizer_id: None, filename: Some("tile_stack_bertb_ebf_cerebras.py"), lineno: Some(686), bass_funcname: Some("bertb_load__late_sync"), kernel_name: Some("test_tile_stack_bertb_ebf_cerebras:timed_kernel"), 
E   (The other workers' errors are in this exception's `raised`, and on stderr.)
1 failed
~~~

## Why

In src/bertb/plan.py the change places gm_bm0 at 33024, over wkqv bytes that include q weights from 33120 on. src/bertb/project.py:64 reads these on PE, and the last such group, chunk 2 with j = 1, brings s.pe to 16. The wait in late_sync holds the sync transfers until PE_OUT, 22, and the check passed. With the wait lowered to 15, the run ended in RaceCondition: the gm_bm0 write against the PE read of wkqv, instruction #96, with order only through #95. This isolates the order after that group, not the need for 22 rather than 16, nor the moved queries, gpsimd transfers or split banks. In these runs the transfer onto bytes of a tile read earlier held with a wait past the last read's count and failed with one a count short.

Read before the verdict: src/bertb/plan.py:1-75, src/bertb/project.py:14-93, src/ebf/plan.py:1-80, src/bertb/attend.py:62-141, src/bertb/attend.py:8-62, src/ebf/project.py:1-70, src/ebf/gate.py:1-74, src/ebf/attend.py:14-92, src/ebf/taps.py:1-62.
